# Will this change to a Trainium2 kernel pass its check?

The kernel runs 3 model parts in a row (f5, fnetb, gmlpl) on the 8 cores of one Trainium2 chip. It is written with Tile and Bass and kept as a source tree under src/, which a build step joins into one file. The check builds it, runs it in the instruction-level simulator with the race detector on, and compares the outputs with a reference. The source before the change passes.

## The change

~~~diff
--- a/src/common/norms.py
+++ b/src/common/norms.py
@@ -20,20 +20,14 @@
         rstd(self.env, self.mv[:, 1:2], self.mv[:, 1:2], self.eps)
     def center(self, out, src):
         self.nc.vector.tensor_scalar(out, src, self.mv[:, 0:1], self.mv[:, 1:2], ALU.subtract, ALU.mult)
-    def spread(self, rows, packed):
-        n, width = 128 // self.G, packed.shape[1]
-        for g in (2, 0, 3, 1) if self.G == 4 else range(self.G):
-            copy = self.nc.vector.tensor_copy if g < self.G // 2 else self.nc.scalar.copy
-            copy(rows[:, width * g:width * g + width], packed[n * g:n * g + n, :])
-    def apply(self, src, gain, bias, tmp, out=None, rows=None):
+    def apply(self, src, gain, bias, tmp, out):
         self.nc.vector.scalar_tensor_tensor(tmp, src, self.mv[:, 0:1], gain, ALU.subtract, ALU.mult)
-        if out is not None:
-            self.nc.vector.scalar_tensor_tensor(out, tmp, self.mv[:, 1:2], bias, ALU.mult, ALU.add)
-            return
-        n, width = 128 // self.G, tmp.shape[1]
-        for g in range(self.G):
-            at = slice(n * g, n * g + n)
-            self.nc.vector.scalar_tensor_tensor(rows[:, width * g:width * g + width], tmp[at], self.mv[at, 1:2], bias[at], ALU.mult, ALU.add)
+        self.nc.vector.scalar_tensor_tensor(out, tmp, self.mv[:, 1:2], bias, ALU.mult, ALU.add)
+def spread(nc, rows, groups, pieces=None, act=(2,)):
+    n, w = 128 // groups, rows.shape[1] // groups
+    for g in pieces or range(1, groups):
+        copy = nc.scalar.copy if g in act else nc.vector.tensor_copy
+        copy(rows[0:n, w * g:w * g + w], rows[n * g:n * g + n, 0:w])
 def rstd(env, out, var, eps):
     env.nc.vector.tensor_scalar(out, var, eps, None, ALU.add)
     env.nc.gpsimd.tensor_tensor(out, out, env.consts.minus_half[0:out.shape[0], 0:out.shape[1]], ALU.pow)
--- a/src/common/packed.py
+++ b/src/common/packed.py
@@ -26,8 +26,8 @@
     return mm
 def two(first, second, n_k):
     return lambda k, col, width: (first if k < n_k else second)(k % n_k, col, width)
-def row_picks(ident, src, rows, lo, width):
-    return [(ident[0:src.shape[0], rows.start:rows.stop], src[:, lo:lo + width], 0, width)]
+def row_picks(ident, src, rows, lo, width, n=64):
+    return [(ident[0:n, rows.start:rows.stop], src[0:n, lo:lo + width], 0, width)]
 def picks(ident, src, n, w, rows, lo, width):
     out, at = [], lo
     while at < lo + width:
--- a/src/f5/attention.py
+++ b/src/f5/attention.py
@@ -5,14 +5,15 @@
 from src.f5 import config as C
 UNITS = [(h, g) for g in (1, 2, 0) for h in range(2)]
 BUSY = {4: 0, 5: 1, 6: 2}
-def cols(g, q):
-    return slice(256 * g + q, 256 * g + 256, 2)
+LAST_LATE = 3
+def cols(q):
+    return slice(q, 256, 2)
 class Attention:
     def __init__(self, env, q, k, v, values):
         self.env, self.nc, self.q, self.k, self.v, self.values = env, env.nc, q, k, v, values
         self.neg, self.rec = env.sb("neg_m", [128, 12]), env.sb("rec", [128, 2, 2, 1], F32)
         self.p = [env.sb(f"p{h}", [128, 6, C.T]) for h in range(2)]
-        self.out = {g.name: env.sb(f"mix_{g.name}", [128, g.slots, 128]) for g in (C.LATE, C.EARLY)}
+        self.out = {g: env.sb(f"mix{g}", [128, 2, 128]) for g in range(3)}
         self.s_ps = [env.ps(f"s_ps{i}", 2 * i, (128, 2, 512)) for i in range(2)]
         self.e_ps = [env.ps(f"e_ps{i}", 4 + i, (128, 2, 256)) for i in range(2)]
         self.m_ps, self.o_ps = env.ps("m_ps", 6, (1, 2, 128)), env.ps("o_ps", 7)
@@ -23,7 +24,7 @@
         (h, g), ps = UNITS[unit], self.s_ps[j]
         s.need("pe", self.free.get(f"s{j}"))
         for u in range(2):
-            mm = self.nc.tensor.matmul(ps[:, u, 0:384], self.q[h][:, cols(g, j)], self.k[h][:, 384 * u:384 * u + 384], start=True, stop=True)
+            mm = self.nc.tensor.matmul(ps[:, u, 0:384], self.q[h][g][:, cols(j)], self.k[h][:, 384 * u:384 * u + 384], start=True, stop=True)
         s.need("dve", s.mark("pe", mm))
         at = 2 * unit + j
         red = self.nc.vector.tensor_reduce(self.neg[:, at:at + 1], ps[:, :, 0:384], mybir.AxisListType.XY, ALU.max, negate=True)
@@ -34,7 +35,7 @@
         for j in range(2):
             mm = self.nc.tensor.matmul(self.m_ps[:, j, :], self.neg[:, 2 * unit + j:2 * unit + j + 1], self.env.consts.ident[:], start=True, stop=True)
         s.need("act", s.mark("pe", mm))
-        row = self.q[h][64:65, 256 * g:256 * g + 256].rearrange("a (p q) -> a q p", q=2)
+        row = self.q[h][g][64:65, :].rearrange("a (p q) -> a q p", q=2)
         self.free["m"] = self.rowed[unit] = s.mark("act", self.nc.scalar.copy(row, self.m_ps[:]))
     def weights(self, s, unit, tiles):
         h, g = UNITS[unit]
@@ -45,7 +46,7 @@
             s.need("pe", self.rowed[unit], self.free.get(f"e{b}"))
             for j in range(2):
                 r = slice(128 * (i + j), 128 * (i + j) + 128)
-                mm = self.nc.tensor.matmul(self.e_ps[b][:, j, :], self.k[h][:, r], self.q[h][:, tokens], start=True, stop=True)
+                mm = self.nc.tensor.matmul(self.e_ps[b][:, j, :], self.k[h][:, r], self.q[h][g][:], start=True, stop=True)
             s.need("act", s.mark("pe", mm))
             exp = self.nc.scalar.activation(self.p[h][:, i:i + 2, tokens], self.e_ps[b][:], ACT.Exp, scale=0.125)
             self.free[f"e{b}"] = self.weighed[unit] = s.mark("act", exp)
@@ -54,21 +55,24 @@
         s.need("pe", self.weighed[unit], self.valued, self.free.get("o"))
         for j in range(2):
             for i in range(6):
-                mm = self.nc.tensor.matmul(ps[:, j, h, :], self.p[h][:, i, cols(g, j)], self.v[:, i, h, :], start=i == 0, stop=i == 5)
+                mm = self.nc.tensor.matmul(ps[:, j, h, :], self.p[h][:, i, 256 * g:256 * g + 256][:, cols(j)], self.v[:, i, h, :], start=i == 0, stop=i == 5)
         self.multiplied[unit] = s.mark("pe", mm)
     def finish(self, s, unit, out):
         ps = self.o_ps[:, 0:260].rearrange("p (q h e) -> p q h e", q=2, h=2)
         s.need("dve", self.multiplied[unit])
         s.need("dve", s.mark("dve", self.nc.vector.reciprocal(self.rec[:], ps[:, :, :, 64:65])))
         rec = self.rec[:].to_broadcast([128, 2, 2, 64])
-        div = self.nc.vector.tensor_tensor(out.rearrange("p q (h e) -> p q h e", h=2), ps[:, :, :, 0:64], rec, ALU.mult)
+        div = self.nc.vector.tensor_tensor(out[:].rearrange("p q (h e) -> p q h e", h=2), ps[:, :, :, 0:64], rec, ALU.mult)
         self.free["o"] = s.mark("dve", div)
-        return self.free["o"]
-    def run(self, extras):
-        slots = {1: self.out["late"][:, 0:2], 2: self.out["late"][:, 2:4], 0: self.out["early"][:, 0:2]}
-        extras, used = extras
-        tiles = [*self.q, *self.k, self.v, self.neg, self.rec, *self.p, *self.e_ps, self.m_ps, self.o_ps,
-                 "ident", "zeros", *self.values.tiles(), *used]
+        s.ready(self.free["o"], out)
+    def close(self, s, unit):
+        self.product(s, unit)
+        h, g = UNITS[unit]
+        if h == 1:
+            self.finish(s, unit, self.out[g])
+    def run(self):
+        tiles = [*(t for head in self.q for t in head), *self.k, self.v, self.neg, self.rec, *self.p, *self.e_ps, self.m_ps, self.o_ps,
+                 "ident", "zeros", *self.values.tiles()]
         with Section(self.env, "attention", tiles) as s:
             for j in range(2):
                 self.maximum(s, 0, j)
@@ -86,6 +90,8 @@
                     self.free["o"] = self.valued = s.mark("act", take())
                 if unit < 4:
                     self.maximum(s, unit + 2, 0)
+                if unit == LAST_LATE + 1:
+                    self.close(s, LAST_LATE)
                 if unit < 5:
                     self.append(s, unit + 1)
                 if unit < 6:
@@ -94,18 +100,11 @@
                     self.maximum(s, unit + 2, 1)
                 else:
                     s.need("pe", self.free["s0"], self.free["s1"])
-                    if unit in extras:
-                        self.free["s0"] = extras[unit](s, self.s_ps[0])
                     mm = fill(self.env, BUSY[unit], self.s_ps[1][:, 0, :])
                 if unit == 6:
                     s.ready(s.mark("pe", mm), *self.s_ps)
                     s.ready(self.free["s0"], *self.s_ps)
-                if unit >= 1:
-                    self.product(s, unit - 1)
-                if unit >= 1 and UNITS[unit - 1][0] == 1:
-                    g = UNITS[unit - 1][1]
-                    token = self.finish(s, unit - 1, slots[g])
-                    if g != 1:
-                        s.ready(token, self.out["late" if g else "early"])
+                if unit >= 1 and unit - 1 != LAST_LATE:
+                    self.close(s, unit - 1)
         return self.out
 
--- a/src/f5/block.py
+++ b/src/f5/block.py
@@ -7,16 +7,13 @@
     x = env.sb(f"x_{group.name}", [128, group.W])
     env.stream.load(x, own_rows(x, env.ins["f5_x"], group.first, group.n_sets, env.pid, group.G))
     return x
-def turned_mix(env, group, got, banks):
-    nc = env.nc
-    mixT = env.sb(f"mixT_{group.name}", [128, 8, group.rows])
-    for g in range(group.n_sets):
-        ps = env.ps(f"got_ps{g}_{group.name}", banks[g], (128, 2, 128), BF)
-        for q in range(2):
-            landed = nc.tensor.transpose(ps[:, q, :], got[:, 2 * g + q, :], env.consts.ident[:])
-        out = mixT[:, :, 32 * g:32 * g + 32].rearrange("e r (p q) -> e q r p", q=2)
-        (nc.scalar.copy if g or group is C.EARLY else nc.vector.tensor_copy)(out, ps[:].rearrange("e q (r p) -> e q r p", r=8))
-    return mixT, landed
+def turn_mix(env, group, g, got, mixT, bank):
+    nc, ps = env.nc, env.ps(f"got_ps{g}_{group.name}", bank, (128, 2, 128), BF)
+    for q in range(2):
+        landed = nc.tensor.transpose(ps[:, q, :], got[:, q, :], env.consts.ident[:])
+    out = mixT[:, :, 32 * g:32 * g + 32].rearrange("e r (p q) -> e q r p", q=2)
+    (nc.scalar.copy if g or group is C.EARLY else nc.vector.tensor_copy)(out, ps[:].rearrange("e q (r p) -> e q r p", r=8))
+    return landed
 def modulated(nc, group, scale, shift):
     n, nb = group.rows, group.W // 128
     def take(engine, j, out, turned):
@@ -28,21 +25,25 @@
                 last = nc.vector.tensor_scalar(out[:, at], turned[:, at], scale[:, kt:kt + 1], shift[:, kt:kt + 1], ALU.mult, ALU.add)
         return last
     return take
-def run(env, group, got, x, gates, columns, w, banks, keep_warm, busy, meanwhile=lambda: None):
+def run(env, group, got, x, gates, columns, w, banks, before, busy, meanwhile):
     nc, n, W, name = env.nc, group.rows, group.W, group.name
-    ps = env.ps(f"o_ps_{name}", banks[2])
-    packed.bias_first(nc, ps, group.G, W, W, w["bo"])
-    mixT, landed = turned_mix(env, group, got, banks)
-    if group is C.LATE:
-        env.stream.hold(landed)
+    mixT = env.sb(f"mixT_{name}", [128, 8, n])
+    for g, mine in enumerate(got):
+        landed = turn_mix(env, group, g, mine, mixT, banks[g])
+        if mine is got[-1]:
+            ps = env.ps(f"o_ps_{name}", banks[2])
+            packed.bias_first(nc, ps, group.G, W, W, w["bo"])
+        if group is C.LATE and mine is got[-1]:
+            env.stream.hold(landed)
+        yield
     packed.rows_by_weight(nc, ps, group.G, W, W, lambda k: mixT[:, k, :], w["wo"], 8, opens=False)
     yield
     tmp, x1 = env.fp(f"tmp_{name}", [128, W]), env.fp(f"x1_{name}", [128, W])
     nc.vector.tensor_tensor(tmp[:], ps[:, 0:W], gates[0][:], ALU.mult)
     nc.vector.tensor_tensor(x1[:], tmp[:], x[:], ALU.add)
     yield
-    warm(env, 2 if group is C.LATE else 0)
-    norm = norms.Norm(env, f"ln_{name}", group.G, C.EPS, banks[0], keep_warm)
+    warm(env, before)
+    norm = norms.Norm(env, f"ln_{name}", group.G, C.EPS, banks[0])
     norm.measure(x1[:])
     meanwhile()
     norm.root()
@@ -58,18 +59,19 @@
     ps = core.down_ps
     yield
     nc.vector.tensor_tensor(tmp[:], ps[:, 0:W], gates[1][:], ALU.mult)
-    y = env.sb(f"y_{name}", [n, 1024])
-    for lo, hi in ((0, 512), (512, 768), (768, 1024)):
-        for g in range(lo // W, -(-hi // W)):
-            a, b = max(lo, W * g), min(hi, W * g + W)
-            at, c = slice(n * g, n * g + n), slice(a - W * g, b - W * g)
-            nc.vector.tensor_tensor(y[:, a:b], tmp[at, c], x1[at, c], ALU.add)
-        if lo == 512:
+    y = env.sb(f"y_{name}", [128, 1024])
+    nc.vector.tensor_tensor(y[:, 0:W], tmp[:], x1[:], ALU.add)
+    for lo, hi in ((W, 768), (768, 1024)):
+        while lo < hi:
+            g, c = divmod(lo, W)
+            size = min(W - c, hi - lo)
+            nc.vector.tensor_copy(y[0:n, lo:lo + size], y[n * g:n * g + n, c:c + size])
+            lo += size
+        if hi == 768:
             yield y
     return y
-def store(env, group, every, first, width):
-    for g in range(group.n_sets):
-        lo = 256 * (group.first + g)
-        rows = env.outs[0][lo:lo + 256, first:first + width].rearrange("(p q) c -> p q c", q=2)
-        env.nc.sync.dma_start(rows, every[:, 2 * g:2 * g + 2, 0:width])
+def store(env, sets, first, width):
+    for g, every in sets.items():
+        rows = env.outs[0][256 * g:256 * g + 256, first:first + width].rearrange("(p q) c -> p q c", q=2)
+        env.nc.sync.dma_start(rows, every)
 
--- a/src/f5/config.py
+++ b/src/f5/config.py
@@ -21,15 +21,15 @@
 WUP = Blocks("wup", 8, HID, 1, "f5_mod", "f5_early")
 WDOWN = Blocks("wdown", 16, D, 4, ["f5_front", "f5_sent", "f5_sent", "f5_sent"], "f5_early")
 WEIGHTS = [WO, WUP, WDOWN]
-BUFFERS = {"mod_rows": ([32, 512], F32), "mod_rest": ([32, 2, 512], F32), "got_late": ([128, 4, 128], BF), "got_early": ([128, 2, 128], BF),
-           "y_late_all": ([128, 4, 768], BF)}
+BUFFERS = {"mod_rows": ([32, 512], F32), "mod_rest": ([32, 2, 512], F32), **{f"got{g}": ([128, 2, 128], BF) for g in range(3)},
+           **{f"y{g}_all": ([128, 2, 768], BF) for g in (2, 1)}}
 REST_BUFFERS = {"y_early_all": ([128, 2, 1024], BF), "y_late_end": ([128, 4, 256], BF)}
 PLAN = [
     ("condr", 256, "start", "f5_front"), ("cond_t", 512, "start", "f5_front"), ("cond_s", 512, "start", "f5_front"),
     ("cond_c", 32, "start", "f5_qkv"), ("bmod", 2048, "start", "f5_qkv"), ("mod_mine", 2048, "start", "f5_front"),
     ("mod_mine_b", 4096, "f5_mod", "f5_qkv"), ("vT0", 768, "f5_qkv", "f5_att"), ("vT1", 768, "f5_qkv", "f5_att"), ("mod_rows", 2048, "start", "f5_qkv"), ("mod_rest", 4096, "start", "f5_ffn"),
     ("mod_c", 64, "f5_mod", "f5_qkv"), ("mod1", 32, "f5_mod", "f5_qkv"), ("mod0", 32, "f5_mod", "f5_qkv"),
-    ("mod_c2", 64, "f5_att", "f5_att"), ("mod_scale", 32, "f5_att", "f5_early"), ("mod_shift", 32, "f5_att", "f5_early"),
+    ("mod_c2", 64, "f5_att", "f5_out"), ("mod_scale", 32, "f5_att", "f5_early"), ("mod_shift", 32, "f5_att", "f5_early"),
     ("x_st0", 64, "start", "f5_qkv"), ("x_st1", 64, "start", "f5_qkv"), ("x_mv0", 32, "start", "f5_qkv"), ("x_mv1", 32, "start", "f5_qkv"),
     ("xhat0", 2048, "x0", "f5_mod"), ("xhat1", 2048, "x0", "f5_mod"), ("xT0", 6144, "x0", "f5_att"), ("xT1", 6144, "x0", "f5_att"),
     ("bqkv", 768, "start", "f5_qkv"), ("c_q", 32, "f5_mod", "f5_qkv"), ("c_k", 32, "f5_mod", "f5_qkv"), ("c_v", 32, "f5_mod", "f5_att"),
@@ -37,20 +37,21 @@
     ("rope_f", 1536, "start", "f5_qkv"), ("cosT", 1536, "f5_mod", "f5_qkv"), ("sinT", 1536, "f5_mod", "f5_qkv"),
     ("rope_c0", 768, "f5_qkv", "f5_qkv"), ("rope_c1", 768, "f5_qkv", "f5_qkv"),
     ("rope_s0", 768, "f5_qkv", "f5_qkv"), ("rope_s1", 768, "f5_qkv", "f5_qkv"),
-    ("q_a0", 1536, "x1", "f5_att"), ("q_a1", 1536, "x1", "f5_att"),
+    *((f"q_a{_h}{_g}", 512, "x1", "f5_att") for _h in range(2) for _g in range(3)),
     ("k_a0", 1536, "x1", "f5_att"), ("k_a1", 1536, "x1", "f5_att"),
     ("v_a", 1568, "x1", "f5_att"), ("neg_m", 32, "f5_att", "f5_att"),
     ("p0", 9216, "f5_att", "f5_att"), ("p1", 9216, "f5_att", "f5_att"), ("rec", 64, "f5_att", "f5_att"),
-    ("y_late_all", 6144, "start", "fn1_mix"), ("y_late_end", 2048, "fn1_mix", "gm_in"), ("y_early_all", 4096, "fn1_mix", "gm_in"),
+    ("y1_all", 3072, "start", "fn1_mix"), ("y2_all", 3072, "start", "fn1_mix"), ("y_late_end", 2048, "fn1_mix", "gm_in"), ("y_early_all", 4096, "fn1_mix", "gm_in"),
 ]
 for _g, _b in ((LATE, "f5_ffn"), (EARLY, "f5_early")):
     _n, _w = _g.name, _g.W
     PLAN += [(f"gate_a_{_n}", 4 * _w, "f5_att", _b), (f"gate_f_{_n}", 4 * _w, "f5_att", _b), (f"x_{_n}", 2 * _w, "f5_mod" if _g is LATE else "start", _b),
-             (f"mix_{_n}", 256 * _g.slots, "f5_att", "f5_out"), (f"got_{_n}", 256 * _g.slots, "start", "f5_out"),
              (f"mixT_{_n}", 16 * _g.rows, "f5_out", "f5_out"), (f"tmp_{_n}", 4 * _w, "f5_out", _b),
              (f"x1_{_n}", 4 * _w, "f5_out", _b), (f"h_{_n}", 2 * _w, "f5_out", _b),
              (f"y_{_n}", 2048, "f5_ffn", "gm_in")]
     PLAN += norms.plan(f"ln_{_n}", _g.G, "f5_out", _b) + ffn.plan(_n, _w, 2 * _w, "f5_out", _b)
+for _g in range(3):
+    PLAN += [(f"mix{_g}", 512, "f5_att", "f5_out"), (f"got{_g}", 512, "start", "f5_out")]
 PLAN += [(f"x{_i}", 2048, "start" if _i < 2 else "x0", "f5_mod") for _i in range(6)]
 PLAN += [(f"wmod{_m}", 2048, "start" if _m < 2 else "x0", "f5_mod" if _m < 2 else "f5_qkv") for _m in range(6)]
 PLAN += [(f"w{_n}", 2048, "x0", "f5_qkv") for _n in "kqv"] + [(f"w{_n}_m", 2048, "f5_qkv", "f5_att") for _n in "kqv"]
--- a/src/f5/layer.py
+++ b/src/f5/layer.py
@@ -56,43 +56,49 @@
         env.enter(name)
     rest = modulation.Rest(env, sc, w["wmod"], w["bmod"])
     k1 = projection.begin(wk, 384, 768)
+    rest.take(env)
     projection.end(k0, ck, k)
     wq = qkv.scale(env, "q", g1, 8)
     cq = qkv.column(env, "q", w["bqkv"], m0, 1)
     q1 = projection.begin(wq, 256, 512)
     projection.end(k1, ck, k)
     wv = qkv.scale(env, "v", g1, 8)
-    values = qkv.Values(env, xT, v, wv, qkv.column(env, "v", w["bqkv"], m0, 1))
+    values = qkv.Values(env, xT, v, wv, qkv.column(env, "v", w["bqkv"], m0, 3))
     values.first(2)
     q2 = projection.begin(wq, 512, 768)
     projection.end(q1, cq, q)
-    rest.take(env)
+    rest = rest.send(env, ex)
     q0 = projection.begin(wq, 0, 256)
     projection.end(q2, cq, q)
     projection.end(q0, cq, q)
-    return Attention(env, *heads, values), rest.send(env, ex)
+    return Attention(env, *heads, values), rest
 def run(env, ex):
     w = env.w
     heads = qkv.open_heads(env)
     attention, rest = head(env, ex, heads)
     env.enter("f5_att")
     gmlpl_tables.mask(env, w["gm_pos"][0])
-    side = modulation.Late(env, rest, C.LATE)
-    mixed = attention.run(side.extras())
-    columns = (side.scale, side.shift, side.scale, side.shift)
-    got = {"late": ex.scatter("got_late", mixed["late"][:])}
+    mixed = attention.run()
+    got = {g: ex.scatter(f"got{g}", mixed[g][:]) for g in (1, 2)}
     env.stream.hold(ex.cc.last_trigger)
     env.enter("f5_sent")
-    got["early"] = ex.scatter("got_early", mixed["early"][:])
-    gates = {"late": [side.gate], "early": []}
+    got[0] = ex.scatter("got0", mixed[0][:])
+    side = modulation.Late(env, rest, 3)
+    columns, gates = (side.scale, side.shift, side.scale, side.shift), {"late": [], "early": []}
     def spread(group, which, name, bank):
         gates[group.name].append(modulation.spread(env, rest, group, which, name, bank))
-    late = block.run(env, C.LATE, got["late"], w["own_late"], gates["late"], columns, w, (0, 1, 2, 3, 3, 7), 2, 4,
-                     lambda: spread(C.LATE, 5, "gate_f", 5))
-    early = block.run(env, C.EARLY, got["early"], w["own_early"], gates["early"], columns, w, (4, 5, 6, 6, 6, 0), 4, 3)
+    late = block.run(env, C.LATE, [got[1], got[2]], w["own_late"], gates["late"], columns, w, (0, 1, 2, 3, 3, 7), 3, 4,
+                     lambda: (next(early), warm(env, 2)))
+    early = block.run(env, C.EARLY, [got[0]], w["own_early"], gates["early"], columns, w, (4, 5, 6, 6, 6, 0), 0, 3, lambda: warm(env, 6))
+    next(late)
+    warm(env, 1, 5)
+    next(late)
+    spread(C.LATE, 2, "gate_a", 4)
     next(late)
     env.enter("f5_out")
+    side.finish()
     next(early)
+    spread(C.LATE, 5, "gate_f", 5)
     next(late)
     next(late)
     env.enter("f5_norm")
@@ -103,7 +109,7 @@
     spread(C.EARLY, 5, "gate_f", 2)
     warm(env, 9, 1)
     y_late = next(late)
-    every = ex.gather_rows("y_late_all", y_late[:, 0:768], (0, 1))
+    every = {s: ex.gather_rows(f"y{1 + s}_all", y_late[32 * s:32 * s + 32, 0:768]) for s in (1, 0)}
     run_to_end(late)
     for _ in range(2):
         next(early)
@@ -112,14 +118,13 @@
         fnetb_tables.columns(env, sub, 1 + sub)
     fnetb_tables.affine(env, 0, "a", (4, 5))
     w["pos"] = gmlpl_tables.token_weights(env, *w["gm_pos"])
-    warm(env, 9, 3)
     return every, y_late, early
 def send_rest(ex, y_late, y_early):
-    ex.gather_rows("y_early_all", y_early[:], (0,))
+    ex.gather_rows("y_early_all", y_early[0:32, :])
     ex.gather_rows("y_late_end", y_late[:, 768:1024], (0, 1))
 def store_late(env, every):
-    block.store(env, C.LATE, every, 0, 768)
+    block.store(env, {1 + s: every[s][:] for s in (0, 1)}, 0, 768)
 def store_rest(env, ex):
-    block.store(env, C.LATE, ex["y_late_end"], 768, 256)
-    block.store(env, C.EARLY, ex["y_early_all"], 0, 1024)
+    block.store(env, {1 + s: ex["y_late_end"][:, 2 * s:2 * s + 2, :] for s in (0, 1)}, 768, 256)
+    block.store(env, {0: ex["y_early_all"][:]}, 0, 1024)
 
--- a/src/f5/modulation.py
+++ b/src/f5/modulation.py
@@ -82,22 +82,14 @@
     nc.vector.tensor_copy(m0[:].rearrange("p (h k) -> p h k", h=2), vector(both, 0))
     return g1, m0
 class Late:
-    def __init__(self, env, rest, group):
-        self.env, self.rest, self.group = env, rest, group
-        self.both, self.scale, self.shift = env.fp("mod_c2", [128, 4, 4]), env.fp("mod_scale", [128, 8]), env.fp("mod_shift", [128, 8])
-        self.gate = env.fp(f"gate_a_{group.name}", [128, group.W])
-    def extras(self):
-        return {4: self.spread, 5: self.columns}, [self.rest, self.both, self.scale, self.shift, self.gate, "eye", "sum4_b"]
-    def columns(self, s, ps):
-        nc = self.env.nc
-        mm, reduce = columns(self.env, ps[:, 1, 0:128].rearrange("p (k r) -> p k r", k=4), self.both, self.rest[:, 0, :])
-        s.need("dve", s.mark("pe", mm))
-        s.need("dve", s.mark("dve", reduce()))
-        s.mark("dve", nc.vector.tensor_scalar(self.scale[:].rearrange("p (h k) -> p h k", h=2), vector(self.both, 1), 1.0, None, ALU.add))
-        return s.mark("dve", nc.vector.tensor_copy(self.shift[:].rearrange("p (h k) -> p h k", h=2), vector(self.both, 0)))
-    def spread(self, s, ps):
-        s.need("dve", s.mark("pe", spread_matmuls(self.env, ps[:, 0, :], self.rest, self.group, 2)))
-        return s.mark("dve", self.env.nc.vector.tensor_copy(self.gate[:], ps[:, 0, 0:self.group.W]))
+    def __init__(self, env, rest, bank):
+        self.env, self.both = env, env.fp("mod_c2", [128, 4, 4])
+        self.scale, self.shift = env.fp("mod_scale", [128, 8]), env.fp("mod_shift", [128, 8])
+        self.reduce = columns(env, env.ps("mod_c2_ps", bank, (128, 4, 32))[:], self.both, rest[:, 0, :])[1]
+    def finish(self):
+        self.reduce()
+        self.env.nc.vector.tensor_scalar(self.scale[:].rearrange("p (h k) -> p h k", h=2), vector(self.both, 1), 1.0, None, ALU.add)
+        self.env.nc.vector.tensor_copy(self.shift[:].rearrange("p (h k) -> p h k", h=2), vector(self.both, 0))
 def spread_matmuls(env, ps, rest, group, which):
     n, w = group.rows, group.W
     for i, part in enumerate(pair(rest)):
--- a/src/f5/qkv.py
+++ b/src/f5/qkv.py
@@ -24,12 +24,12 @@
     nc.scalar.copy(col[:], ps[:])
     return col
 def open_heads(env):
-    q, k = [[env.sb(f"{name}_a{h}", [128, C.T]) for h in range(2)] for name in "qk"]
-    return q, k, env.sb("v_a", [128, 6, 2, 65])
+    q = [[env.sb(f"q_a{h}{g}", [128, 256]) for g in range(3)] for h in range(2)]
+    return q, [env.sb(f"k_a{h}", [128, C.T]) for h in range(2)], env.sb("v_a", [128, 6, 2, 65])
 def fill(env, heads):
     q, k, v = heads
     env.nc.vector.memset(v[:, :, :, 64:65], 1.0)
-    for tile in (*k, *q):
+    for tile in (*k, *(t for head in q for t in head)):
         env.nc.gpsimd.memset(tile[64:128, :], 0.0)
 def row_of_ones(env, k):
     for lo in (0, 384):
@@ -72,14 +72,15 @@
                 nc.tensor.matmul(ps[:, at - lo:at - lo + size], w[:, k, :], self.xT[u][:, k, first:first + size], start=k == 0, stop=k == 7)
             at += size
         return i, ps, lo, hi
-    def end(self, begun, col, heads):
+    def end(self, begun, col, out):
         i, ps, lo, hi = begun
-        nc, n, out = self.nc, hi - lo, self.env.ps(f"rot_ps{i}", (7, 1)[i])
+        nc, n, ps2 = self.nc, hi - lo, self.env.ps(f"rot_ps{i}", (7, 1)[i])
         parts = [self.env.sb(f"rope_{name}{i}", [128, 384]) for name in "cs"]
         for part, table in zip(parts, self.tables):
             nc.vector.scalar_tensor_tensor(part[:, 0:n], ps[:, 0:n], col[:], table[:, lo:hi], ALU.add, ALU.mult)
-        nc.tensor.matmul(out[:, 0:n], self.env.consts.ident[:], parts[0][:, 0:n], start=True, stop=False)
-        nc.tensor.matmul(out[:, 0:n], self.rope[:, 0:128], parts[1][:, 0:n], start=False, stop=True)
+        nc.tensor.matmul(ps2[:, 0:n], self.env.consts.ident[:], parts[0][:, 0:n], start=True, stop=False)
+        nc.tensor.matmul(ps2[:, 0:n], self.rope[:, 0:128], parts[1][:, 0:n], start=False, stop=True)
         for h in range(2):
-            nc.scalar.copy(heads[h][0:64, lo:hi], out[64 * h:64 * h + 64, 0:n])
+            rows = out[h][lo // 256][0:64, :] if isinstance(out[h], list) else out[h][0:64, lo:hi]
+            nc.scalar.copy(rows, ps2[64 * h:64 * h + 64, 0:n])
 
--- a/src/fnetb/config.py
+++ b/src/fnetb/config.py
@@ -19,7 +19,7 @@
 FIRST_BUFFERS |= {f"m0_got{g}q{q}": ([128, D], BF) for g in (1, 0) for q in range(2)}
 LAST_BUFFERS |= {f"m1_got{g}q{q}": ([128, D], BF) for g in (1, 0) for q in range(2)}
 PLAN = [
-    ("ct_rows", 1024, "f5_mod", "f5_ffn"), ("st_rows", 1024, "f5_mod", "f5_ffn"), ("ct", 1024, "f5_out", "fn1_mix"), ("landed", 32, "fn0_mix", "fn1_mix"),
+    ("ct_rows", 1024, "f5_mod", "f5_ffn"), ("st_rows", 1024, "f5_mod", "f5_ffn"), ("ct", 1024, "f5_out", "fn1_mix"), ("landed", 32, "fn0_mix", "gm_mix"),
     ("bup_c0", 32, "f5_ffn", "f5_early"), ("bup_c1", 32, "f5_ffn", "gm_mix"),
     ("x_next", 1536, "fn0_ffn", "fn1_mix"),
 ]
@@ -34,7 +34,7 @@
                  (f"{_t}_hidT", 1536, _a, _b), *((f"{_t}_part{_q}", 1536, _a, _b) for _q in range(2)), (f"{_t}_tmp", 768, _a, _b)]
         PLAN += norms.plan(f"ln_b{_s}{_g}", 4, _a, _b)
 for _g in range(2):
-    PLAN += [(f"x1_all{_g}", 3072, "start", "fn1_mix"), (f"fn0{_g}_out", 384, "fn0_ffn", "f5_early"), (f"fn1{_g}_out", 384, "fn1_ffn", "end"), (f"y1_rows{_g}", 1536, "fn1_ffn", "end"), (f"y1_all{_g}", 3072, "fn1_mix", "end")]
+    PLAN += [(f"x1_all{_g}", 3072, "start", "fn1_mix"), (f"fn0{_g}_rows", 1536, "fn0_ffn", "f5_early"), (f"fn1{_g}_rows", 1536, "fn1_ffn", "end"), (f"y1_all{_g}", 3072, "fn1_mix", "end")]
 for _w in WEIGHTS:
     PLAN += _w.plan()
 
--- a/src/fnetb/ffn.py
+++ b/src/fnetb/ffn.py
@@ -18,17 +18,19 @@
     norm = norms.Norm(env, f"ln_b{sub}{g}", 4, C.EPS, banks[1], keep_warm, before)
     norm.measure(ps[:, 0:W])
     norm.root()
-    tmp, out = env.fp(f"{tag}_tmp", [128, W]), env.sb(f"{tag}_out", [128, W]) if sub else None
-    rows = None if sub else env.x_next[32 * g:32 * g + 32, :]
-    norm.apply(ps[:, 0:W], w[f"gb{sub}"][:], w[f"bb{sub}"][:], tmp[:], out and out[:], rows)
+    rows = env.sb(f"{tag}_rows", [128, C.D])
+    norm.apply(ps[:, 0:W], w[f"gb{sub}"][:], w[f"bb{sub}"][:], env.fp(f"{tag}_tmp", [128, W])[:], rows[:, 0:W])
     if sub == 0:
-        yield ex.gather_rows(f"x1_all{g}", rows)
+        norms.spread(nc, rows, 4)
+        every = ex.gather_rows(f"x1_all{g}", rows[0:32, :])
+        nc.scalar.copy(env.x_next[32 * g:32 * g + 32, :], rows[0:32, :])
+        yield every
     else:
-        yield out
-        result = env.sb(f"y1_rows{g}", [32, C.D])
-        for c in range(4):
-            nc.scalar.copy(result[:, W * c:W * c + W], out[32 * c:32 * c + 32, :])
-        ex.gather_rows(f"y1_all{g}", result[:])
+        yield rows
+        norms.spread(nc, rows, 4, (1, 2), (1, 2))
+        yield
+        norms.spread(nc, rows, 4, (3,), (3,))
+        ex.gather_rows(f"y1_all{g}", rows[0:32, :])
 def store(env, ex, g):
     (env.nc.sync if g else env.nc.scalar).dma_start(env.outs[1][256 * g:256 * g + 256, :].rearrange("(p q) c -> p q c", q=2), ex[f"y1_all{g}"][:])
 
--- a/src/fnetb/layer.py
+++ b/src/fnetb/layer.py
@@ -8,16 +8,17 @@
     *C.WUP[0].entries("fnetb_w_m0up"), *C.WDOWN[0].entries("fnetb_w_m0down"),
     *C.WUP[1].entries("fnetb_w_m1up"), *C.WDOWN[1].entries("fnetb_w_m1down"),
 ]
+def landed(env, values):
+    return env.nc.scalar.copy(env.sb("landed", [1, 8])[:], values)
 def resume(env, tiles, stage):
-    landed = env.sb("landed", [1, 8])
-    env.stream.hold(env.nc.scalar.copy(landed[:], tiles[-1][0:1, 0, 0:8]))
+    env.stream.hold(landed(env, tiles[-1][0:1, 0, 0:8]))
     env.enter(stage)
-def first(env, ex, every, tiles, own, meanwhile):
+def first(env, ex, every, tiles, own, begun, meanwhile):
     resume(env, tiles, "fn0_mix")
-    x1 = mixing.run(env, 0, every, tiles, own)
+    x1 = mixing.run(env, 0, every, tiles, own, begun)
     env.enter("fn0_ffn")
     env.x_next = env.sb("x_next", [64, C.D])
-    one, two = ffn.run(env, ex, 0, 1, x1, (0, 1, 2, 3, 4), keep_warm=11, before=2), ffn.run(env, ex, 0, 0, x1, (5, 6, 0, 1, 5), keep_warm=4, before=2)
+    one, two = ffn.run(env, ex, 0, 1, x1, (0, 1, 2, 3, 4), keep_warm=7, before=2), ffn.run(env, ex, 0, 0, x1, (5, 6, 0, 1, 5), keep_warm=4, before=2)
     next(one)
     next(two)
     meanwhile[0]()
--- a/src/fnetb/mixing.py
+++ b/src/fnetb/mixing.py
@@ -41,7 +41,8 @@
     norm = norms.Norm(env, f"ln_a{sub}", 2, C.EPS, 3, 6, 2)
     norm.measure(ps[:, 0:C.W])
     norm.root()
-    x1 = env.sb(f"m_rows{sub}", [64, C.D])
-    norm.apply(ps[:, 0:C.W], w[f"ga{sub}"][:], w[f"ba{sub}"][:], env.fp(f"fn_tmp{sub}", [128, C.W])[:], rows=x1)
+    x1 = env.sb(f"m_rows{sub}", [128, C.D])
+    norm.apply(ps[:, 0:C.W], w[f"ga{sub}"][:], w[f"ba{sub}"][:], env.fp(f"fn_tmp{sub}", [128, C.W])[:], x1[:, 0:C.W])
+    norms.spread(env.nc, x1, C.G)
     return x1
 
--- a/src/gmlpl/config.py
+++ b/src/gmlpl/config.py
@@ -14,7 +14,7 @@
     ("wpos", 1024, "f5_mod", "gm_mix"), ("wposT", 1024, "f5_ffn", "gm_out"), ("bpos", 512, "f5_mod", "gm_mix"),
     ("gm_gain", 32, "fn0_ffn", "gm_in"), ("gm_bias", 32, "fn0_ffn", "gm_in"), ("side_b", 1536, "fn1_ffn", "gm_in"),
     ("gate_b", 32, "fn1_ffn", "gm_mix"), ("wside_m", 4608, "f5_early", "gm_in"), ("wgate_m", 4608, "fn1_ffn", "gm_in"), ("g_s", 768, "fn1_ffn", "gm_mix"),
-    ("b_s", 768, "fn1_ffn", "gm_mix"), ("h_rows", 1536, "fn1_ffn", "gm_in"), ("h_hat", 384, "fn1_ffn", "gm_in"),
+    ("b_s", 768, "fn1_ffn", "gm_mix"), ("h_rows", 1536, "fn1_ffn", "gm_in"),
     ("h_all", 3072, "fn1_mix", "gm_in"), ("gm_xT", 3072, "gm_in", "gm_in"), ("side", 1536, "gm_in", "gm_mix"),
     ("side_st", 64, "gm_in", "gm_mix"), ("side_row", 512, "gm_in", "gm_mix"), ("side_got", 512, "fn1_mix", "gm_mix"),
     ("side_ev", 384, "gm_in", "gm_mix"), ("side_mv", 32, "gm_in", "gm_mix"), ("side_rs", 32, "gm_in", "gm_mix"), ("side_tmp", 1536, "gm_mix", "gm_mix"),
--- a/src/gmlpl/enter.py
+++ b/src/gmlpl/enter.py
@@ -16,9 +16,8 @@
     norm = norms.Norm(env, "ln_in", 4, C.EPS, 1, 4)
     norm.measure(ps[:, 0:256])
     norm.root()
-    h = env.sb("h_rows", [32, C.INPUT])
-    hat = env.sb("h_hat", [128, 192])
-    norm.center(hat[:], y1[:])
-    norm.spread(h, hat)
-    return ex.gather_rows("h_all", h[:])
+    h = env.sb("h_rows", [128, C.INPUT])
+    norm.center(h[:, 0:192], y1[:, 0:192])
+    norms.spread(env.nc, h, 4)
+    return ex.gather_rows("h_all", h[0:32, :])
 
--- a/src/gmlpl/layer.py
+++ b/src/gmlpl/layer.py
@@ -12,7 +12,7 @@
     every = enter.run(env, ex, y1)
     yield
     env.enter("gm_in")
-    b = split.Split(env, "gm", 6, (0, 1, 2, 3))
+    b = split.Split(env, "gm", 6, (0, 1, 2, 3, 4))
     side, row = spatial.side_columns(env, b, every, folded.w["side"], folded.rows)
     got = ex.gather("side_got", row[:], "R s t -> S (R s) t")
     yield
--- a/src/gmlpl/spatial.py
+++ b/src/gmlpl/spatial.py
@@ -7,13 +7,13 @@
     nc, k = env.nc, env.consts
     side, st = env.sb("side", [128, 2, C.MINE]), env.fp("side_st", [128, 2, 6])
     row = env.fp("side_row", [12, 128])
-    b.open_banks()
+    b.open_banks(5)
     with Section(env, "side", [b.xT, every, side, st, wside, bside, "ident", "ones", "eye", "zeros"]) as s:
-        tokens, taken = b.turn(s, every), []
         banks = [b.bank(s) for q in range(2)]
         for ps, i in banks:
             for part in range(2):
                 packed.full(nc, ps[:, 0:C.MINE], k.ones[0:1, 0:128], bside[:, part, :], part == 0, False)
+        tokens, taken = b.turn(s, every), []
         for q, (ps, i) in enumerate(banks):
             for j in range(6):
                 if j % 2 == 0:
--- a/src/schedule.py
+++ b/src/schedule.py
@@ -27,8 +27,11 @@
                 env.enter("x0")
                 every, late, early = f5.run(env, ex)
                 fillers = (lambda: (next(early), fnetb_tables.affine(env, 0, "b", (2, 3)),
-                                    fnetb_tables.affine(env, 1, "a", (2, 3)), warm(env, 8)), lambda: env.enter("f5_early"))
-                x = fnetb.first(env, ex, lambda s: every[:, s, :], [every], late, fillers)
+                                    fnetb_tables.affine(env, 1, "a", (2, 3)), warm(env, 2)), lambda: env.enter("f5_early"))
+                slot = lambda s: every[s // 2][:, s % 2, :]
+                begun = mixing.begin(env, 0, slot, every[1])
+                warm(env, 2, 3)
+                x = fnetb.first(env, ex, slot, [every[1], every[0]], late, begun, fillers)
                 early = run_to_end(early)
                 env.w["folded"] = gmlpl_tables.Folded(env, 1)
                 env.w["folded"].fold("side", env.w["gm_side"][0])
@@ -57,14 +60,17 @@
     gm = gmlpl.run(env, ex, y1)
     next(gm)
     next(cold)
-    warm(env, 13, 4)
+    warm(env, 3, 4)
     f5.send_rest(ex, late, early)
     next(gm)
-    next(hot, None)
+    next(hot)
     next(cold)
     next(gm)
+    next(cold)
+    f5.store_rest(env, ex)
+    fnetb.landed(env, ex["side_got"][0:1, 0:8])
+    next(hot, None)
     next(cold, None)
-    f5.store_rest(env, ex)
     next(gm)
     for g in (1, 0):
         fnetb.store_set(env, ex, g)
~~~

## Review

The diff renames buffers, moves lifetimes in the PLAN lists and splits modulation.Late, which is now made in f5_sent and finished in f5_out. This look starts from the first hunk of src/f5/config.py: which stages do the weight blocks, the buffers and mod_c2 live in, and how are those lifetimes written?

~~~text
$ cat -n src/f5/config.py | sed -n '1,62p'
1	from src.common import ffn, norms
2	from src.common.cores import EIGHT
3	from src.common.env import BF, F32
4	from src.common.stream import Blocks
5	T, D, HID, HEADS, DH = 768, 1024, 2048, 2, 64
6	EPS = 1e-6
7	SHARDS = {
8	    "f5_cond": (None, EIGHT), "f5_w_mod": (EIGHT, None),
9	    "f5_w_q": (None, EIGHT), "f5_w_k": (None, EIGHT), "f5_w_v": (None, EIGHT),
10	    "f5_b_q": (EIGHT,), "f5_b_k": (EIGHT,), "f5_b_v": (EIGHT,),
11	}
12	class Group:
13	    def __init__(self, name, first, n_sets):
14	        self.name, self.first, self.n_sets = name, first, n_sets
15	        self.slots = 2 * n_sets
16	        self.rows = 32 * n_sets
17	        self.G = 128 // self.rows
18	        self.W = D // self.G
19	LATE, EARLY = Group("late", 1, 2), Group("early", 0, 1)
20	WO = Blocks("wo", 8, D, 4, "f5_mod", "f5_out")
21	WUP = Blocks("wup", 8, HID, 1, "f5_mod", "f5_early")
22	WDOWN = Blocks("wdown", 16, D, 4, ["f5_front", "f5_sent", "f5_sent", "f5_sent"], "f5_early")
23	WEIGHTS = [WO, WUP, WDOWN]
24	BUFFERS = {"mod_rows": ([32, 512], F32), "mod_rest": ([32, 2, 512], F32), "got_late": ([128, 4, 128], BF), "got_early": ([128, 2, 128], BF),
25	           "y_late_all": ([128, 4, 768], BF)}
26	REST_BUFFERS = {"y_early_all": ([128, 2, 1024], BF), "y_late_end": ([128, 4, 256], BF)}
27	PLAN = [
28	    ("condr", 256, "start", "f5_front"), ("cond_t", 512, "start", "f5_front"), ("cond_s", 512, "start", "f5_front"),
29	    ("cond_c", 32, "start", "f5_qkv"), ("bmod", 2048, "start", "f5_qkv"), ("mod_mine", 2048, "start", "f5_front"),
30	    ("mod_mine_b", 4096, "f5_mod", "f5_qkv"), ("vT0", 768, "f5_qkv", "f5_att"), ("vT1", 768, "f5_qkv", "f5_att"), ("mod_rows", 2048, "start", "f5_qkv"), ("mod_rest", 4096, "start", "f5_ffn"),
31	    ("mod_c", 64, "f5_mod", "f5_qkv"), ("mod1", 32, "f5_mod", "f5_qkv"), ("mod0", 32, "f5_mod", "f5_qkv"),
32	    ("mod_c2", 64, "f5_att", "f5_att"), ("mod_scale", 32, "f5_att", "f5_early"), ("mod_shift", 32, "f5_att", "f5_early"),
33	    ("x_st0", 64, "start", "f5_qkv"), ("x_st1", 64, "start", "f5_qkv"), ("x_mv0", 32, "start", "f5_qkv"), ("x_mv1", 32, "start", "f5_qkv"),
34	    ("xhat0", 2048, "x0", "f5_mod"), ("xhat1", 2048, "x0", "f5_mod"), ("xT0", 6144, "x0", "f5_att"), ("xT1", 6144, "x0", "f5_att"),
35	    ("bqkv", 768, "start", "f5_qkv"), ("c_q", 32, "f5_mod", "f5_qkv"), ("c_k", 32, "f5_mod", "f5_qkv"), ("c_v", 32, "f5_mod", "f5_att"),
36	    ("cs", 768, "start", "f5_qkv"), ("csT", 1536, "f5_mod", "f5_qkv"), ("rope", 768, "f5_mod", "f5_qkv"),
37	    ("rope_f", 1536, "start", "f5_qkv"), ("cosT", 1536, "f5_mod", "f5_qkv"), ("sinT", 1536, "f5_mod", "f5_qkv"),
38	    ("rope_c0", 768, "f5_qkv", "f5_qkv"), ("rope_c1", 768, "f5_qkv", "f5_qkv"),
39	    ("rope_s0", 768, "f5_qkv", "f5_qkv"), ("rope_s1", 768, "f5_qkv", "f5_qkv"),
40	    ("q_a0", 1536, "x1", "f5_att"), ("q_a1", 1536, "x1", "f5_att"),
41	    ("k_a0", 1536, "x1", "f5_att"), ("k_a1", 1536, "x1", "f5_att"),
42	    ("v_a", 1568, "x1", "f5_att"), ("neg_m", 32, "f5_att", "f5_att"),
43	    ("p0", 9216, "f5_att", "f5_att"), ("p1", 9216, "f5_att", "f5_att"), ("rec", 64, "f5_att", "f5_att"),
44	    ("y_late_all", 6144, "start", "fn1_mix"), ("y_late_end", 2048, "fn1_mix", "gm_in"), ("y_early_all", 4096, "fn1_mix", "gm_in"),
45	]
46	for _g, _b in ((LATE, "f5_ffn"), (EARLY, "f5_early")):
47	    _n, _w = _g.name, _g.W
48	    PLAN += [(f"gate_a_{_n}", 4 * _w, "f5_att", _b), (f"gate_f_{_n}", 4 * _w, "f5_att", _b), (f"x_{_n}", 2 * _w, "f5_mod" if _g is LATE else "start", _b),
49	             (f"mix_{_n}", 256 * _g.slots, "f5_att", "f5_out"), (f"got_{_n}", 256 * _g.slots, "start", "f5_out"),
50	             (f"mixT_{_n}", 16 * _g.rows, "f5_out", "f5_out"), (f"tmp_{_n}", 4 * _w, "f5_out", _b),
51	             (f"x1_{_n}", 4 * _w, "f5_out", _b), (f"h_{_n}", 2 * _w, "f5_out", _b),
52	             (f"y_{_n}", 2048, "f5_ffn", "gm_in")]
53	    PLAN += norms.plan(f"ln_{_n}", _g.G, "f5_out", _b) + ffn.plan(_n, _w, 2 * _w, "f5_out", _b)
54	PLAN += [(f"x{_i}", 2048, "start" if _i < 2 else "x0", "f5_mod") for _i in range(6)]
55	PLAN += [(f"wmod{_m}", 2048, "start" if _m < 2 else "x0", "f5_mod" if _m < 2 else "f5_qkv") for _m in range(6)]
56	PLAN += [(f"w{_n}", 2048, "x0", "f5_qkv") for _n in "kqv"] + [(f"w{_n}_m", 2048, "f5_qkv", "f5_att") for _n in "kqv"]
57	for _w in WEIGHTS:
58	    PLAN += _w.plan()
~~~

PLAN entries are name, bytes, first stage and last stage; mod_c2 lies in f5_att only, mod_rest lives until f5_ffn, the late gates until f5_ffn. The diff also lengthens landed in src/fnetb/config.py. What weights and buffers does that file place, and in which stages?

~~~text
$ cat -n src/fnetb/config.py | sed -n '1,41p'
1	from src.common import norms
2	from src.common.cores import EIGHT
3	from src.common.env import BF
4	from src.common.stream import Blocks
5	T, D, HID, MINE = 512, 768, 3072, 384
6	EPS = 1e-6
7	ROWS, G, W = 64, 2, 384
8	SHARDS = {}
9	for _s in range(2):
10	    SHARDS |= {f"fnetb_w_m{_s}up": (None, EIGHT), f"fnetb_b_m{_s}up": (EIGHT,), f"fnetb_w_m{_s}down": (EIGHT, None)}
11	COS_D = Blocks("cd", 6, D, 3, "f5_out", "fn1_mix")
12	SIN_D = Blocks("sd", 6, D, 3, "f5_out", "fn1_mix")
13	WUP = [Blocks(f"wup{s}", 6, MINE, 6, ("fn0_mix", "fn0_rest")[s], ("f5_early", "gm_mix")[s]) for s in range(2)]
14	WDOWN = [Blocks(f"wdown{s}", 3, D, 3, ("fn0_mix", "fn1_mix")[s], ("f5_early", "gm_mix")[s]) for s in range(2)]
15	WEIGHTS = [COS_D, SIN_D, *WUP, *WDOWN]
16	GATHERED = [128, 2, D], BF
17	FIRST_BUFFERS = {f"{name}{g}": GATHERED for g in (1, 0) for name in ("m0_all", "x1_all")}
18	LAST_BUFFERS = {f"{name}{g}": GATHERED for g in (1, 0) for name in ("m1_all", "y1_all")}
19	FIRST_BUFFERS |= {f"m0_got{g}q{q}": ([128, D], BF) for g in (1, 0) for q in range(2)}
20	LAST_BUFFERS |= {f"m1_got{g}q{q}": ([128, D], BF) for g in (1, 0) for q in range(2)}
21	PLAN = [
22	    ("ct_rows", 1024, "f5_mod", "f5_ffn"), ("st_rows", 1024, "f5_mod", "f5_ffn"), ("ct", 1024, "f5_out", "fn1_mix"), ("landed", 32, "fn0_mix", "fn1_mix"),
23	    ("bup_c0", 32, "f5_ffn", "f5_early"), ("bup_c1", 32, "f5_ffn", "gm_mix"),
24	    ("x_next", 1536, "fn0_ffn", "fn1_mix"),
25	]
26	for _s, _m, _end in ((0, "fn0_mix", "f5_early"), (1, "fn1_mix", "gm_mix")):
27	    PLAN += [(f"uT{_s}", 1536, _m, _m), (f"fn_tmp{_s}", 1536, _m, _m), (f"m_rows{_s}", 1536, _m, _end), (f"m_out{_s}", 768, _m, _m)] + norms.plan(f"ln_a{_s}", G, _m, _m)
28	    PLAN += [(f"{_k}_a{_s}", 768, ("f5_ffn", "fn0_ffn")[_s], _m) for _k in "gb"] + [(f"{_k}_b{_s}", 384, ("fn0_ffn", "fn1_ffn")[_s], _end) for _k in "gb"]
29	    for _g in (1, 0):
30	        _a, _b = (("fn0_ffn", "f5_early"), ("fn1_ffn", "gm_mix" if _g == 0 else "fn1_ffn"))[_s]
31	        _first = "start" if _s == 0 else "fn1_mix"
32	        _t = f"fn{_s}{_g}"
33	        PLAN += [(f"m{_s}_all{_g}", 3072, _first, _b), *((f"m{_s}_got{_g}q{_q}", 1536, _first, _b) for _q in range(2)), (f"{_t}_xT", 3072, _a, _b),
34	                 (f"{_t}_hidT", 1536, _a, _b), *((f"{_t}_part{_q}", 1536, _a, _b) for _q in range(2)), (f"{_t}_tmp", 768, _a, _b)]
35	        PLAN += norms.plan(f"ln_b{_s}{_g}", 4, _a, _b)
36	for _g in range(2):
37	    PLAN += [(f"x1_all{_g}", 3072, "start", "fn1_mix"), (f"fn0{_g}_out", 384, "fn0_ffn", "f5_early"), (f"fn1{_g}_out", 384, "fn1_ffn", "end"), (f"y1_rows{_g}", 1536, "fn1_ffn", "end"), (f"y1_all{_g}", 3072, "fn1_mix", "end")]
38	for _w in WEIGHTS:
39	    PLAN += _w.plan()
~~~

The first hunks move lifetimes, so the stage order and the placing rule matter. Where in src/ are PLAN lists placed into SBUF, stages entered and streams held?

~~~text
$ grep -rnE 'STAGES|PLAN\b|def (enter|hold|place|sb|fp|ps|load|ready|need|mark|gather_rows|scatter|warm|fill|columns|begin)\b|class ' src
src/gmlpl/config.py:13:PLAN = [
src/gmlpl/config.py:26:    PLAN += _w.plan()
src/gmlpl/tables.py:31:class Folded:
src/schedule.py:11:STAGES = ["start", "x0", "x1", "f5_mod", "f5_front", "f5_qkv", "f5_att", "f5_sent", "f5_out", "f5_norm", "f5_ffn",
src/schedule.py:15:    plan = consts.PLAN + f5_config.PLAN + fnetb_config.PLAN + gmlpl_config.PLAN
src/schedule.py:17:        env = Env(tc, ins, outs, Arena(sbuf, psum, plan, STAGES, LIMIT))
src/common/warm.py:2:def warm(env, n, bank=BANK):
src/common/warm.py:5:def fill(env, n, ps):
src/common/section.py:3:class Section:
src/common/section.py:36:    def mark(self, engine, instruction):
src/common/section.py:40:    def need(self, engine, *tokens):
src/common/section.py:51:    def ready(self, token, *tiles):
src/common/arena.py:41:class Arena:
src/common/split.py:5:class Split:
src/common/stream.py:16:class Stream:
src/common/stream.py:21:    def load(self, tile, pieces, engine=None, run=None):
src/common/stream.py:34:    def hold(self, ins):
src/common/stream.py:43:class Row:
src/common/stream.py:50:class Blocks:
src/common/stream.py:63:    def load(self, env, src, stage=None, engine=None, tiles=None):
src/common/consts.py:6:PLAN = [
src/common/consts.py:23:class Consts:
src/common/env.py:4:class Env:
src/common/env.py:10:    def enter(self, stage):
src/common/env.py:14:    def sb(self, name, shape, dtype=BF):
src/common/env.py:16:    def fp(self, name, shape):
src/common/env.py:18:    def ps(self, name, bank, shape=(128, 512), dtype=F32):
src/common/ffn.py:8:class Ffn:
src/common/exchange.py:3:class Round:
src/common/exchange.py:17:    def gather_rows(self, name, rows, sets=(0,)):
src/common/exchange.py:21:    def scatter(self, name, in_):
src/common/norms.py:3:class Norm:
src/fnetb/mixing.py:6:def begin(env, sub, every, tile):
src/fnetb/config.py:21:PLAN = [
src/fnetb/config.py:27:    PLAN += [(f"uT{_s}", 1536, _m, _m), (f"fn_tmp{_s}", 1536, _m, _m), (f"m_rows{_s}", 1536, _m, _end), (f"m_out{_s}", 768, _m, _m)] + norms.plan(f"ln_a{_s}", G, _m, _m)
src/fnetb/config.py:28:    PLAN += [(f"{_k}_a{_s}", 768, ("f5_ffn", "fn0_ffn")[_s], _m) for _k in "gb"] + [(f"{_k}_b{_s}", 384, ("fn0_ffn", "fn1_ffn")[_s], _end) for _k in "gb"]
src/fnetb/config.py:33:        PLAN += [(f"m{_s}_all{_g}", 3072, _first, _b), *((f"m{_s}_got{_g}q{_q}", 1536, _first, _b) for _q in range(2)), (f"{_t}_xT", 3072, _a, _b),
src/fnetb/config.py:35:        PLAN += norms.plan(f"ln_b{_s}{_g}", 4, _a, _b)
src/fnetb/config.py:37:    PLAN += [(f"x1_all{_g}", 3072, "start", "fn1_mix"), (f"fn0{_g}_out", 384, "fn0_ffn", "f5_early"), (f"fn1{_g}_out", 384, "fn1_ffn", "end"), (f"y1_rows{_g}", 1536, "fn1_ffn", "end"), (f"y1_all{_g}", 3072, "fn1_mix", "end")]
src/fnetb/config.py:39:    PLAN += _w.plan()
(67 lines in all)
~~~

COS_D and SIN_D (src/fnetb/config.py lines 11 and 12) start in f5_out, the stage into which mod_c2 now reaches. The grep shows Arena at src/common/arena.py line 41. How does the arena assign offsets, and does it order a new tile after a dead one or a stage?

~~~text
$ cat -n src/common/arena.py | sed -n '1,80p'
1	import random
2	from concourse import mybir
3	ALIGN = 32
4	BANK = 2048
5	SEEDS = 60
6	def haste(placed, at, size, a, b):
7	    cost = 0
8	    for lo, hi, x, y in placed:
9	        if lo < at + size and at < hi:
10	            gap = a - y if y < a else x - b
11	            cost += {1: 8, 2: 3, 3: 1}.get(gap, 0)
12	    return cost
13	def fit(plan, stages, order, limit):
14	    placed, out, total = [], {}, 0
15	    for i in order:
16	        name, size, first, last = plan[i]
17	        a, b = stages.index(first), stages.index(last)
18	        size, at = -(-size // ALIGN) * ALIGN, 0
19	        for lo, hi, x, y in sorted(placed):
20	            if x <= b and a <= y and lo < at + size and at < hi:
21	                at = hi
22	        if at + size > limit:
23	            return None
24	        total += haste(placed, at, size, a, b)
25	        placed.append((at, at + size, a, b))
26	        out[name] = at
27	    return total, out
28	def solve(plan, stages, limit):
29	    assert len({e[0] for e in plan}) == len(plan), "two entries share a name"
30	    assert all(stages.index(a) <= stages.index(b) for _, _, a, b in plan), "an entry ends before it starts"
31	    fits = []
32	    for seed in range(SEEDS):
33	        rnd = random.Random(seed)
34	        weight = [e[1] * (1 + (0.5 * rnd.random() if seed else 0)) for e in plan]
35	        fits.append(fit(plan, stages, sorted(range(len(plan)), key=lambda i: -weight[i]), limit))
36	    fits = [f for f in fits if f]
37	    assert fits, f"no fit within {limit}; bytes per stage: {peaks(plan, stages)}"
38	    return min(fits, key=lambda f: f[0])[1]
39	def peaks(plan, stages):
40	    return {s: sum(size for _, size, a, b in plan if stages.index(a) <= i <= stages.index(b)) for i, s in enumerate(stages)}
41	class Arena:
42	    def __init__(self, sbuf, psum, plan, stages, limit):
43	        self.sbuf, self.psum = sbuf, psum
44	        self.offsets = solve(plan, stages, limit)
45	        self.sizes = {name: size for name, size, _, _ in plan}
46	    def tile(self, name, shape, dtype):
47	        words = 1
48	        for n in shape[1:]:
49	            words *= n
50	        size = words * mybir.dt.size(dtype)
51	        assert size <= self.sizes[name], f"{name}: {size} bytes, {self.sizes[name]} planned"
52	        return self.sbuf.tile(shape, dtype, name=name, offset=self.offsets[name])
53	    def bank(self, name, first, shape=(128, 512), dtype=mybir.dt.float32):
54	        return self.psum.tile(list(shape), dtype, name=name, offset=first * BANK)
~~~

The arena keeps tiles whose stages overlap apart and chooses among the fits by a cost on short stage gaps; no order between old and new tile is set there; mod_c2 in f5_out cannot share bytes with cd or sd. The diff splits scatter and gather_rows, so Round, at src/common/exchange.py line 3, is next: how are buffers, sets and row slices handled?

~~~text
$ cat -n src/common/exchange.py | sed -n '1,60p'
1	from contextlib import contextmanager
2	from src.common.cores import ALL
3	class Round:
4	    def __init__(self, env, cc, buffers):
5	        self.env, self.cc, self.buffers = env, cc, buffers
6	        self.sems = dict(zip(buffers, cc.sems))
7	    def __getitem__(self, name):
8	        return self.buffers[name]
9	    def _send(self, name, transfers, how, sizes):
10	        buf = self.buffers[name]
11	        inc = sum(self.cc.remote_dma_broadcast_einops(out, in_, remote_sem=self.sems[name], sizes=sizes or None, **{how: pattern})
12	                  for out, in_, pattern in transfers)
13	        self.cc.wait_inc(self.sems[name], inc, acquire=[buf[:]])
14	        return buf
15	    def gather(self, name, in_, pattern, **sizes):
16	        return self._send(name, [(self.buffers[name][:], in_, pattern)], "repeat", sizes)
17	    def gather_rows(self, name, rows, sets=(0,)):
18	        buf = self.buffers[name]
19	        moves = [(buf[:, 2 * i:2 * i + 2, :], rows[32 * s:32 * s + 32, :], "R (p q) c -> S (R p) q c") for i, s in enumerate(sets)]
20	        return self._send(name, moves, "repeat", {"p": 16})
21	    def scatter(self, name, in_):
22	        flat = lambda t: t.rearrange("p a b -> p (a b)") if len(t.shape) == 3 else t
23	        return self._send(name, [(flat(self.buffers[name][:]), flat(in_), "R (S p) f -> S (R p) f")], "rearrange", {})
24	    def scatter_parts(self, name, parts):
25	        return [self.scatter(f"{name}q{q}", part[:]) for q, part in enumerate(parts)]
26	@contextmanager
27	def round_of(env, shapes):
28	    buffers = {name: env.sb(name, *spec) for name, spec in shapes.items()}
29	    with env.tc.collective(replica_groups=ALL, shared_outs=[b[:] for b in buffers.values()], sems=len(buffers)) as cc:
30	        yield Round(env, cc, buffers)
~~~

Each buffer has its own semaphore and gather_rows slices rows itself, so the split buffers keep one count each. The diff adds a call of mixing.begin for sub 0, with only every[1] as the tile. Does begin in src/fnetb/mixing.py read only sets of that tile, and which tiles and banks does it take?

~~~text
$ cat -n src/fnetb/mixing.py | sed -n '1,50p'
1	from src.common import norms, packed
2	from src.common.section import Section
3	from src.common.warm import warm
4	from src.fnetb import config as C
5	HALVES = ((0, 1, 2, 6, 7, 8), (3, 4, 5, 9, 10, 11))
6	def begin(env, sub, every, tile):
7	    ps, ct = [env.ps(f"u_ps{sub}{i}", i, (128, 3, 128)) for i in range(2)], env.w["ct"]
8	    with Section(env, f"mixing{sub}_1", [*ps, ct, tile]) as s:
9	        for half in range(2):
10	            for j in range(3):
11	                f = 128 * (3 * half + j)
12	                for slot in (2, 3):
13	                    mm = env.nc.tensor.matmul(ps[half][:, j, :], every(slot)[:, f:f + 128], ct[:, slot].rearrange("p h i -> p (h i)"), start=j == 0 and slot == 2, stop=False)
14	        s.mark("pe", mm)
15	    return ps
16	def products(env, sub, every, tiles, own, begun=None):
17	    nc, w, ident = env.nc, env.w, env.consts.ident
18	    uT, ps = env.sb(f"uT{sub}", [128, 6, 128]), begun or [env.ps(f"u_ps{sub}{i}", i, (128, 3, 128)) for i in range(2)]
19	    out, ready = env.ps(f"y_ps{sub}", 2), []
20	    with Section(env, f"mixing{sub}", [uT, *ps, out, w["ct"], w["cd"], w["sd"], own, *(tiles[1:] if begun else tiles), "ident"]) as s:
21	        for half in range(2):
22	            for j in range(3):
23	                f = 128 * (3 * half + j)
24	                slots = (0, 1) if begun else (2, 3, 0, 1)
25	                for slot in slots:
26	                    angles = w["ct"][:, slot].rearrange("p h i -> p (h i)")
27	                    mm = nc.tensor.matmul(ps[half][:, j, :], every(slot)[:, f:f + 128], angles, start=slot == 2, stop=slot == 1 and (j == 2 or not begun))
28	            engine, copy = (("act", nc.scalar.copy), ("dve", nc.vector.tensor_copy))[half]
29	            s.need(engine, s.mark("pe", mm))
30	            ready.append(s.mark(engine, copy(uT[:, 3 * half:3 * half + 3, :], ps[half][:])))
31	        lhs = lambda k: uT[:, k % 6, 64 * (k // 6):64 * (k // 6) + 64]
32	        residual = lambda g: packed.row_picks(ident, own, range(64), C.W * g, C.W)
33	        for half, ks in enumerate(HALVES):
34	            s.need("pe", ready[half])
35	            mm = packed.rows_by_weight(nc, out, C.G, C.W, C.W, lhs, packed.two(w["cd"], w["sd"], 6), 12, ks=ks,
36	                                       extra=residual if half else None, opens=not half, closes=bool(half))
37	        s.mark("pe", mm)
38	    return out
39	def run(env, sub, every, tiles, own, begun=None):
40	    ps, w = products(env, sub, every, tiles, own, begun), env.w
41	    norm = norms.Norm(env, f"ln_a{sub}", 2, C.EPS, 3, 6, 2)
42	    norm.measure(ps[:, 0:C.W])
43	    norm.root()
44	    x1 = env.sb(f"m_rows{sub}", [64, C.D])
45	    norm.apply(ps[:, 0:C.W], w[f"ga{sub}"][:], w[f"ba{sub}"][:], env.fp(f"fn_tmp{sub}", [128, C.W])[:], rows=x1)
46	    return x1
~~~

begin multiplies slots 2 and 3, which the new slot lambda takes from every[1], and products then waits for tiles[1:], which is every[0]; that ordering holds. The diff reorders src/schedule.py. Are mixing and fnetb named there, and in which order do gm, hot, cold, stages and sends run?

~~~text
$ cat -n src/schedule.py | sed -n '1,80p'
1	from src.common import consts
2	from src.common.arena import Arena
3	from src.common.env import Env
4	from src.common.exchange import round_of
5	from src.common.order import run as run_to_end
6	from src.common.stream import Stream
7	from src.common.warm import warm
8	from src.f5 import config as f5_config, layer as f5
9	from src.fnetb import config as fnetb_config, layer as fnetb, mixing, tables as fnetb_tables
10	from src.gmlpl import config as gmlpl_config, layer as gmlpl, tables as gmlpl_tables
11	STAGES = ["start", "x0", "x1", "f5_mod", "f5_front", "f5_qkv", "f5_att", "f5_sent", "f5_out", "f5_norm", "f5_ffn",
12	          "fn0_mix", "fn0_ffn", "fn0_rest", "f5_early", "fn1_mix", "fn1_ffn", "fn1_early", "gm_in", "gm_mix", "gm_out", "end"]
13	LIMIT = 212800
14	def run(tc, ins, outs):
15	    plan = consts.PLAN + f5_config.PLAN + fnetb_config.PLAN + gmlpl_config.PLAN
16	    with tc.sbuf_pool(name="sbuf", bufs=1) as sbuf, tc.psum_pool(name="psum", bufs=1) as psum:
17	        env = Env(tc, ins, outs, Arena(sbuf, psum, plan, STAGES, LIMIT))
18	        env.stream = Stream(env)
19	        biases, norms = {**f5.BIASES, **fnetb.BIASES, **gmlpl.BIASES}, {**fnetb.NORM_ROWS, **gmlpl.NORM_ROWS}
20	        rows = [("f5_mod", name, lambda env, n=name: env.stream.row(n, env.ins[biases[n]])) for name in biases]
21	        rows += [("f5_qkv", f"row_{name}", lambda env, n=name: env.stream.row(n, env.ins[norms[n]])) for name in norms]
22	        late = [("f5_front", "late consts", lambda env: env.consts.late(env))]
23	        env.loads = f5.HEAD + f5.loads(rows, fnetb.EARLY_LOADS + gmlpl.EARLY_LOADS) + late + fnetb.LOADS + gmlpl.LOADS
24	        with tc.manual_schedule():
25	            with round_of(env, {**f5_config.BUFFERS, **fnetb_config.FIRST_BUFFERS}) as ex:
26	                env.consts = consts.Consts(env, lambda: env.enter("start"))
27	                env.enter("x0")
28	                every, late, early = f5.run(env, ex)
29	                fillers = (lambda: (next(early), fnetb_tables.affine(env, 0, "b", (2, 3)),
30	                                    fnetb_tables.affine(env, 1, "a", (2, 3)), warm(env, 8)), lambda: env.enter("f5_early"))
31	                x = fnetb.first(env, ex, lambda s: every[:, s, :], [every], late, fillers)
32	                early = run_to_end(early)
33	                env.w["folded"] = gmlpl_tables.Folded(env, 1)
34	                env.w["folded"].fold("side", env.w["gm_side"][0])
35	                begun = mixing.begin(env, 1, x[0], x[1][0])
36	                warm(env, 5)
37	            with round_of(env, {**f5_config.REST_BUFFERS, **fnetb_config.LAST_BUFFERS, **gmlpl_config.BUFFERS}) as ex:
38	                fnetb.resume(env, x[1], "fn1_mix")
39	                f5.store_late(env, every)
40	                tail(env, ex, mixing.run(env, 1, *x, begun), late, early)
41	def tail(env, ex, x1, late, early):
42	    env.enter("fn1_ffn")
43	    hot, cold = fnetb.last(env, ex, 1, x1, (0, 1, 2, 3, 4)), fnetb.last(env, ex, 0, x1, (5, 6, 0, 1, 5))
44	    next(hot)
45	    next(cold)
46	    warm(env, 5)
47	    fnetb_tables.affine(env, 1, "b", (3, 4))
48	    gmlpl_tables.norms(env, (5, 6))
49	    env.w["folded"].fold("gate", env.w["gm_gate"][0])
50	    env.w["folded"].side_bias(*env.w["gm_side"], 3)
51	    warm(env, 4)
52	    env.w["folded"].gate_bias(*env.w["gm_gate"], 4)
53	    warm(env, 1)
54	    next(hot)
55	    next(cold)
56	    y1 = next(hot)
57	    gm = gmlpl.run(env, ex, y1)
58	    next(gm)
59	    next(cold)
60	    warm(env, 13, 4)
61	    f5.send_rest(ex, late, early)
62	    next(gm)
63	    next(hot, None)
64	    next(cold)
65	    next(gm)
66	    next(cold, None)
67	    f5.store_rest(env, ex)
68	    next(gm)
69	    for g in (1, 0):
70	        fnetb.store_set(env, ex, g)
71	    warm(env, 14)
72	    next(gm, None)
~~~

schedule.py imports mixing and fnetb, and gm, hot and cold are generators whose yields must match the new counts; that stays open. The gm hunk gives Split five banks and takes two before b.turn. In src/common/split.py, how are banks opened, rotated, freed and waited for?

~~~text
$ cat -n src/common/split.py | sed -n '1,70p'
1	from src.common import packed
2	from src.common.env import ACT, BF
3	from src.common.section import Section
4	T = 256
5	class Split:
6	    def __init__(self, env, tag, n_blocks, banks):
7	        self.env, self.nc, self.tag, self.n_blocks, self.banks = env, env.nc, tag, n_blocks, banks
8	        self.xT = env.sb(f"{tag}_xT", [128, n_blocks, 2, 128]) if n_blocks else None
9	    def open_banks(self, n=4):
10	        self.ps = [self.env.ps(f"{self.tag}_ps{i}", bank) for i, bank in enumerate(self.banks[:n])]
11	        self.free, self.used = [None] * n, 0
12	    def bank(self, s):
13	        i = self.used % len(self.ps)
14	        self.used += 1
15	        s.touch(self.ps[i])
16	        s.need("pe", self.free[i])
17	        return self.ps[i], i
18	    def turn(self, s, every):
19	        tokens, at = [], 0
20	        for part, engine in enumerate(("dve", "act", "dve")):
21	            n = -(-(self.n_blocks - at) // (3 - part))
22	            ps, i = self.bank(s)
23	            view = ps[:].bitcast(BF)[:, 0:n * 256].rearrange("p (k q t) -> p k q t", k=n, q=2)
24	            for k in range(n):
25	                for q in range(2):
26	                    lo = 128 * (at + k)
27	                    mm = self.nc.tensor.transpose(view[:, k, q, :], every[:, q, lo:lo + 128], self.env.consts.ident[:])
28	            s.need(engine, s.mark("pe", mm))
29	            copy = self.nc.scalar.copy if engine == "act" else self.nc.vector.tensor_copy
30	            self.free[i] = s.mark(engine, copy(self.xT[:, at:at + n], view))
31	            tokens.append(self.free[i])
32	            at += n
33	        return tokens
34	    def inner(self, s, out, w, n_k, bias, tokens, which=range(3)):
35	        last = []
36	        for c in which:
37	            ps, i = self.bank(s)
38	            for k in range(n_k):
39	                if k % 2 == 0:
40	                    s.need("pe", tokens[min(3 * k // n_k, 2)] if tokens else None)
41	                mm = self.nc.tensor.matmul(ps[:, 0:T], w(k, 128 * c, 128), self.xT[:, k].rearrange("p q t -> p (q t)"), start=k == 0, stop=k == n_k - 1)
42	            s.need("act", s.mark("pe", mm))
43	            self.free[i] = s.mark("act", self.nc.scalar.activation(out[:, c, :], ps[:, 0:T], ACT.Gelu_apprx_tanh, bias=bias[:, c:c + 1]))
44	            last.append(self.free[i])
45	        return last
46	    def partial(self, s, parts, zT, w, width, tokens):
47	        half, tokens = width // 2, [None] * (3 - len(tokens)) + tokens
48	        for q in range(2):
49	            for n in range(2):
50	                ps, i = self.bank(s)
51	                for c in range(3):
52	                    s.need("pe", tokens[c])
53	                    mm = packed.full(self.nc, ps[:, 0:half], zT[:, c, 128 * q:128 * q + 128], w(c, half * n, half), c == 0, c == 2)
54	                engine = ("dve", "act")[n]
55	                s.need(engine, s.mark("pe", mm))
56	                copy = self.nc.scalar.copy if n else self.nc.vector.tensor_copy
57	                self.free[i] = s.mark(engine, copy(parts[q][:, half * n:half * n + half], ps[:, 0:half]))
58	                s.ready(self.free[i], parts[q])
59	def block_in_steps(env, tag, every, wup, bup, wdown, width, banks):
60	    b = Split(env, tag, 6, banks)
61	    hidT, parts = env.sb(f"{tag}_hidT", [128, 3, T]), parts_of(env, tag, width)
62	    b.open_banks()
63	    with Section(env, f"{tag}_0", [b.xT, hidT, every, wup, bup, "ident"]) as s:
64	        b.inner(s, hidT, wup, 6, bup, b.turn(s, every), range(2))
65	    yield
66	    b.open_banks()
67	    with Section(env, f"{tag}_1", [b.xT, hidT, wup, bup, wdown]) as s:
68	        b.partial(s, parts, hidT, wdown, width, b.inner(s, hidT, wup, 6, bup, [], range(2, 3)))
69	    return parts
70	def parts_of(env, tag, width):
~~~

The turn in split.py uses three banks, so with two side banks the five opened banks are each used once before any wrap. The src/f5 hunks move column v to bank 3, mod_c2_ps to bank 3 and rest.take earlier. Which banks, yields, steps and stage entries stand in src/f5?

~~~text
$ grep -rnE 'env\.ps\(|next\(|yield|env\.enter\(|def (take|send)|banks\[|\.column\(|Rest\(' src/f5
src/f5/layer.py:27:    next(stage)
src/f5/layer.py:31:    next(stage)
src/f5/layer.py:33:    next(stage)
src/f5/layer.py:36:        env.enter(name)
src/f5/layer.py:39:    next(stage)
src/f5/layer.py:40:    next(tables)
src/f5/layer.py:42:    next(stage)
src/f5/layer.py:45:    next(stage)
src/f5/layer.py:51:    ck = qkv.column(env, "k", w["bqkv"], m0, 1)
src/f5/layer.py:54:    next(stage)
src/f5/layer.py:56:        env.enter(name)
src/f5/layer.py:57:    rest = modulation.Rest(env, sc, w["wmod"], w["bmod"])
src/f5/layer.py:61:    cq = qkv.column(env, "q", w["bqkv"], m0, 1)
src/f5/layer.py:65:    values = qkv.Values(env, xT, v, wv, qkv.column(env, "v", w["bqkv"], m0, 1))
src/f5/layer.py:78:    env.enter("f5_att")
src/f5/layer.py:85:    env.enter("f5_sent")
src/f5/layer.py:93:    next(late)
src/f5/layer.py:94:    env.enter("f5_out")
src/f5/layer.py:95:    next(early)
src/f5/layer.py:96:    next(late)
src/f5/layer.py:97:    next(late)
src/f5/layer.py:98:    env.enter("f5_norm")
src/f5/layer.py:99:    next(late)
src/f5/layer.py:101:    env.enter("f5_ffn")
src/f5/layer.py:105:    y_late = next(late)
src/f5/layer.py:109:        next(early)
src/f5/layer.py:117:def send_rest(ex, y_late, y_early):
src/f5/front.py:22:    ps = env.ps("x_t", 2 + i % 2, (128, 8, 128), BF)
src/f5/front.py:29:    yield
src/f5/front.py:34:        yield
src/f5/rope.py:22:    ps = env.ps("cs_t", 5, (64, 6, 128), BF)
src/f5/rope.py:28:    yield
src/f5/rope.py:32:            ps = env.ps(f"cs_{i}{u}", 4 + 2 * i + u)
src/f5/block.py:14:        ps = env.ps(f"got_ps{g}_{group.name}", banks[g], (128, 2, 128), BF)
src/f5/block.py:22:    def take(engine, j, out, turned):
src/f5/block.py:33:    ps = env.ps(f"o_ps_{name}", banks[2])
src/f5/block.py:39:    yield
src/f5/block.py:43:    yield
src/f5/block.py:45:    norm = norms.Norm(env, f"ln_{name}", group.G, C.EPS, banks[0], keep_warm)
src/f5/block.py:51:    yield
(58 lines in all)
~~~

Yields count out: layer.py lines 93 to 109 pull late five and early three times, the diff adds two late and one early pulls, matching the added yields. Which PSUM banks do Rest, columns, column and the projection take in src/f5?

~~~text
$ grep -rnE '\.ps\(|def (begin|first|column|columns|take|send|spread)|class (Rest|Values|Proj)|banks? = |% 2|\(3, 4|rest\b.*=|reduce' src/f5
src/f5/layer.py:57:    rest = modulation.Rest(env, sc, w["wmod"], w["bmod"])
src/f5/layer.py:77:    attention, rest = head(env, ex, heads)
src/f5/layer.py:88:    def spread(group, which, name, bank):
src/f5/layer.py:117:def send_rest(ex, y_late, y_early):
src/f5/front.py:11:    st = env.fp(f"x_st{i % 2}", [128, 2, 6])
src/f5/front.py:14:    mv = env.fp(f"x_mv{i % 2}", [128, 2])
src/f5/front.py:20:    xhat = env.sb(f"xhat{i % 2}", [128, C.D])
src/f5/front.py:22:    ps = env.ps("x_t", 2 + i % 2, (128, 8, 128), BF)
src/f5/rope.py:22:    ps = env.ps("cs_t", 5, (64, 6, 128), BF)
src/f5/rope.py:32:            ps = env.ps(f"cs_{i}{u}", 4 + 2 * i + u)
src/f5/block.py:14:        ps = env.ps(f"got_ps{g}_{group.name}", banks[g], (128, 2, 128), BF)
src/f5/block.py:22:    def take(engine, j, out, turned):
src/f5/block.py:33:    ps = env.ps(f"o_ps_{name}", banks[2])
src/f5/attention.py:16:        self.s_ps = [env.ps(f"s_ps{i}", 2 * i, (128, 2, 512)) for i in range(2)]
src/f5/attention.py:17:        self.e_ps = [env.ps(f"e_ps{i}", 4 + i, (128, 2, 256)) for i in range(2)]
src/f5/attention.py:18:        self.m_ps, self.o_ps = env.ps("m_ps", 6, (1, 2, 128)), env.ps("o_ps", 7)
src/f5/attention.py:29:        red = self.nc.vector.tensor_reduce(self.neg[:, at:at + 1], ps[:, :, 0:384], mybir.AxisListType.XY, ALU.max, negate=True)
src/f5/attention.py:43:            b = self.exps % 2
src/f5/qkv.py:19:def column(env, name, b, m0, bank):
src/f5/qkv.py:20:    nc, at, ps, col = env.nc, 128 * "qkv".index(name), env.ps(f"c_ps_{name}", bank, (128, 1)), env.fp(f"c_{name}", [128, 1])
src/f5/qkv.py:37:class Values:
src/f5/qkv.py:45:    def first(self, bank):
src/f5/qkv.py:46:        self.project(self.env.ps("v_ps", bank), 0)[1]()
src/f5/qkv.py:52:    def take_second(self, s):
src/f5/qkv.py:62:class Projection:
src/f5/qkv.py:65:    def begin(self, w, lo, hi):
src/f5/qkv.py:66:        i, self.n = self.n % 2, self.n + 1
src/f5/qkv.py:67:        nc, ps, at = self.nc, self.env.ps(f"qk_ps{i}", 5 + i), lo
src/f5/qkv.py:77:        nc, n, out = self.nc, hi - lo, self.env.ps(f"rot_ps{i}", (7, 1)[i])
src/f5/modulation.py:4:FIRST, COLUMNS, ROWS = (0, 1), (3, 4), (2, 5)
src/f5/modulation.py:23:    turned = env.ps("mod_t", 0, (128, 1))
src/f5/modulation.py:35:        self.ps, self.eighth = env.ps(name, bank), env.consts.eighth
src/f5/modulation.py:40:            self.nc.tensor.matmul(out, left(self.which[j // 2]), cut(right(j // 2), j % 2, self.turned), start=start, stop=not start)
src/f5/modulation.py:45:def first(env, product, sc, w):
src/f5/modulation.py:50:def send(ex, mine):
src/f5/modulation.py:52:class Rest:
src/f5/modulation.py:58:    def take(self, env):
src/f5/modulation.py:62:    def send(self, env, ex):
src/f5/modulation.py:69:def columns(env, ps, out, rows, turned=False):
src/f5/modulation.py:74:    return mm, lambda: nc.vector.tensor_reduce(out[:], ps.rearrange("p k (r j) -> p k j r", j=4), mybir.AxisListType.X, ALU.add)
(49 lines in all)
~~~

The grep gives banks 5 and 6 to qk_ps, 7 and 1 to rot_ps, but hides the banks of Rest (src/f5/modulation.py line 52). Does Rest still read its PSUM after take, when column v takes bank 3, and what does columns read that Late now postpones?

~~~text
$ cat -n src/f5/modulation.py | sed -n '28,107p'
28	def cut(tile, half, turned):
29	    if turned:
30	        return tile.rearrange("q (p h k) -> q h p k", p=128, h=2)[:, half]
31	    return tile[:, 512 * half:512 * half + 512]
32	class Product:
33	    def __init__(self, env, name, bank, which, turned=False):
34	        self.nc, self.which, self.turned = env.nc, which, turned
35	        self.ps, self.eighth = env.ps(name, bank), env.consts.eighth
36	    def add(self, left, right, start):
37	        for j in range(4):
38	            out = self.ps[32 * j:32 * j + 32, :]
39	            out = out.rearrange("q (p k) -> q p k", k=4) if self.turned else out
40	            self.nc.tensor.matmul(out, left(self.which[j // 2]), cut(right(j // 2), j % 2, self.turned), start=start, stop=not start)
41	    def bias(self, b):
42	        self.add(lambda m: self.eighth[:, m:m + 1].to_broadcast([6, 32]), lambda i: b[:], True)
43	    def weights(self, sc, w):
44	        self.add(lambda m: sc[:].to_broadcast([128, 32]), lambda i: w[self.which[i]][:], False)
45	def first(env, product, sc, w):
46	    product.weights(sc, w)
47	    mine = env.fp("mod_mine", [128, 512])
48	    env.nc.scalar.copy(mine[:], product.ps[:])
49	    return mine
50	def send(ex, mine):
51	    return ex.gather("mod_rows", mine[0:128:32, :], "R j c -> S (R j) c")
52	class Rest:
53	    def __init__(self, env, sc, w, b):
54	        self.products = [Product(env, f"mod_ps_{i}", (4, 0)[i], which) for i, which in enumerate((ROWS, COLUMNS))]
55	        for product in self.products:
56	            product.bias(b)
57	            product.weights(sc, w)
58	    def take(self, env):
59	        self.mine = env.fp("mod_mine_b", [128, 2, 512])
60	        env.nc.scalar.copy(pair(self.mine)[0], self.products[0].ps[:])
61	        env.nc.scalar.copy(self.mine[:, 0, :], self.products[1].ps[:])
62	    def send(self, env, ex):
63	        high, low = pair(self.mine)
64	        env.nc.vector.tensor_tensor(low, self.products[0].ps[:], high, ALU.subtract)
65	        return ex.gather("mod_rest", self.mine[0:128:32, :, :], "R j b c -> S (R j) b c")
66	def pair(tile):
67	    both = tile[:, 1, :].bitcast(BF)
68	    return both[:, 0:512], both[:, 512:1024]
69	def columns(env, ps, out, rows, turned=False):
70	    nc = env.nc
71	    for k in range(4):
72	        block = rows[:, k:512:4] if turned else rows[:, 128 * k:128 * k + 128]
73	        mm = nc.tensor.transpose(ps[:, k, :], block, env.consts.ident_f[0:32, 0:32])
74	    return mm, lambda: nc.vector.tensor_reduce(out[:], ps.rearrange("p k (r j) -> p k j r", j=4), mybir.AxisListType.X, ALU.add)
75	def vector(out, m):
76	    return out[:].rearrange("p k (m h) -> p m h k", m=2)[:, m]
77	def gain_and_shift(env, rows):
78	    nc, both = env.nc, env.fp("mod_c", [128, 4, 4])
79	    columns(env, env.ps("mod_c_ps", 1, (128, 4, 32))[:], both, rows[:], turned=True)[1]()
80	    g1, m0 = env.fp("mod1", [128, 8]), env.sb("mod0", [128, 8])
81	    nc.vector.tensor_scalar(g1[:].rearrange("p (h k) -> p h k", h=2), vector(both, 1), 1.0, None, ALU.add)
82	    nc.vector.tensor_copy(m0[:].rearrange("p (h k) -> p h k", h=2), vector(both, 0))
83	    return g1, m0
84	class Late:
85	    def __init__(self, env, rest, group):
86	        self.env, self.rest, self.group = env, rest, group
87	        self.both, self.scale, self.shift = env.fp("mod_c2", [128, 4, 4]), env.fp("mod_scale", [128, 8]), env.fp("mod_shift", [128, 8])
88	        self.gate = env.fp(f"gate_a_{group.name}", [128, group.W])
89	    def extras(self):
90	        return {4: self.spread, 5: self.columns}, [self.rest, self.both, self.scale, self.shift, self.gate, "eye", "sum4_b"]
91	    def columns(self, s, ps):
92	        nc = self.env.nc
93	        mm, reduce = columns(self.env, ps[:, 1, 0:128].rearrange("p (k r) -> p k r", k=4), self.both, self.rest[:, 0, :])
94	        s.need("dve", s.mark("pe", mm))
95	        s.need("dve", s.mark("dve", reduce()))
96	        s.mark("dve", nc.vector.tensor_scalar(self.scale[:].rearrange("p (h k) -> p h k", h=2), vector(self.both, 1), 1.0, None, ALU.add))
97	        return s.mark("dve", nc.vector.tensor_copy(self.shift[:].rearrange("p (h k) -> p h k", h=2), vector(self.both, 0)))
98	    def spread(self, s, ps):
99	        s.need("dve", s.mark("pe", spread_matmuls(self.env, ps[:, 0, :], self.rest, self.group, 2)))
100	        return s.mark("dve", self.env.nc.vector.tensor_copy(self.gate[:], ps[:, 0, 0:self.group.W]))
101	def spread_matmuls(env, ps, rest, group, which):
102	    n, w = group.rows, group.W
103	    for i, part in enumerate(pair(rest)):
104	        for g in range(group.G):
105	            half, at = divmod(w * g, 512)
106	            j = 2 * ROWS.index(which) + half
107	            mm = env.nc.tensor.matmul(ps[g * n:g * n + n, 0:w], env.consts.sum4_b[0:32, j:j + 1].to_broadcast([32, n]), part[:, at:at + w], start=i == 0, stop=i == 1)
~~~

Rest sits in banks 4 and 0, and send reads bank 4 after take, while column v takes bank 3; Late's columns reads ident_f, now one stage later. Still open: yields of fnetb, lifetime of ident_f, later bank use after five banks. Where in src/ do the yields, ident_f and the bank uses stand?

~~~text
$ grep -rnE 'yield|ident_f|"eye"|def last|ffn\.run|open_banks|\.bank\(s\)|b\.free|side_got|row_picks' src
src/gmlpl/config.py:12:BUFFERS = {"h_all": ([128, 2, INPUT], BF), "side_got": ([96, 128], F32), **{f"gm_gotq{q}": ([128, D], BF) for q in range(2)}, **{f"y2_all{h}": ([128, 2, D // 2], BF) for h in range(2)}}
src/gmlpl/config.py:19:    ("side_st", 64, "gm_in", "gm_mix"), ("side_row", 512, "gm_in", "gm_mix"), ("side_got", 512, "fn1_mix", "gm_mix"),
src/gmlpl/layer.py:13:    yield
src/gmlpl/layer.py:17:    got = ex.gather("side_got", row[:], "R s t -> S (R s) t")
src/gmlpl/layer.py:18:    yield
src/gmlpl/layer.py:20:    b.open_banks(3)
src/gmlpl/layer.py:24:    yield
src/gmlpl/layer.py:28:    yield
src/gmlpl/leave.py:8:    b.open_banks()
src/gmlpl/spatial.py:10:    b.open_banks()
src/gmlpl/spatial.py:11:    with Section(env, "side", [b.xT, every, side, st, wside, bside, "ident", "ones", "eye", "zeros"]) as s:
src/gmlpl/spatial.py:13:        banks = [b.bank(s) for q in range(2)]
src/gmlpl/spatial.py:23:            b.free[i] = s.mark("act", nc.scalar.activation(side[:, q, :], ps[:, 0:C.MINE], ACT.Gelu_apprx_tanh))
src/gmlpl/spatial.py:24:            s.need("dve", b.free[i])
src/gmlpl/spatial.py:26:        ps, i = b.bank(s)
src/gmlpl/spatial.py:29:        mm = nc.tensor.transpose(ps[0:12, 0:128], st[:].rearrange("p q s -> p (q s)"), k.ident_f[:])
src/gmlpl/spatial.py:31:        b.free[i] = s.mark("dve", nc.vector.tensor_copy(row[:], ps[0:12, 0:128]))
src/gmlpl/spatial.py:32:        s.ready(b.free[i], row)
src/gmlpl/spatial.py:37:    nc.tensor.transpose(ps[:].rearrange("p r q s -> p (r q s)"), got[:], k.ident_f[0:96, 0:96])
src/common/section.py:49:    def last(self, engine):
src/common/split.py:9:    def open_banks(self, n=4):
src/common/split.py:22:            ps, i = self.bank(s)
src/common/split.py:37:            ps, i = self.bank(s)
src/common/split.py:50:                ps, i = self.bank(s)
src/common/split.py:62:    b.open_banks()
src/common/split.py:65:    yield
src/common/split.py:66:    b.open_banks()
src/common/split.py:75:    b.open_banks()
src/common/split.py:80:    yield
src/common/packed.py:29:def row_picks(ident, src, rows, lo, width):
src/common/consts.py:7:    ("eye", 4 * EYE, "start", "end"), ("picks", 4 * (WIDTH - EYE), "start", "end"), ("eighth", 32, "start", "f5_qkv"), ("sum4_b", 32, "start", "f5_ffn"), ("ident", 256, "start", "end"), ("ones", 1024, "start", "end"),
src/common/consts.py:31:        self.eye, self.picks = env.fp("eye", [128, EYE]), env.fp("picks", [128, WIDTH - EYE])
src/common/consts.py:34:        self.ident_f, self.sum4 = self.eye[:, 0:128], self.eye[:, 128:132]
src/common/consts.py:35:        self.same_row = {1: self.ident_f, 2: cut["same2"], 4: cut["same4"]}
src/common/consts.py:48:        env.nc.scalar.copy(self.ident[:], self.ident_f)
src/common/ffn.py:16:    def open_banks(self, up=True, down=True):
src/common/ffn.py:69:        self.open_banks()
src/common/ffn.py:77:        self.open_banks(down=False)
src/common/ffn.py:80:        yield
src/common/ffn.py:81:        self.open_banks(up=False)
(63 lines in all)
~~~

The last grep closed two points: eye, which backs ident_f, lives to the end (src/common/consts.py lines 7 and 34), and the bank after five wraps to one whose free token spatial.py line 23 sets. The yields of src/fnetb/ffn.py were cut off, and section.py and arena headroom stayed unread. Does the changed kernel pass with these three left open?

## Verdict

1. The change splits got, mix, q and late y per set, spreads packed rows inside one tile, and moves the late modulation behind the scatters.
2. mod_c2: finish reads it after f5_out is entered. cd and sd start in f5_out (src/fnetb/config.py 11-12); the new end f5_out keeps mod_c2 apart from them under arena.py line 20. ident_f lives to the end.
3. Banks: mod_c2_ps in bank 3 is read by finish before late step 4; steps 1 to 3 use banks 0 to 2. Rest holds banks 4 and 0 (modulation.py 54), so column v in bank 3 does not touch it.
4. Exchange: one semaphore per buffer (exchange.py 6), and gather_rows slices rows itself (19).
5. begin reads slots 2 and 3, thus every[1]; products waits for every[0] (mixing.py 12, 20, 24).
6. Split: two side banks plus three turn banks make five; the next bank waits on the token of spatial.py 23.
7. f5 steps: late gains two yields and two pulls, early one and one (the late meanwhile).
8. Open: not all of fnetb's own yields were printed; the sub 1 path gains one yield, and hot and cold each gain one pull. Section's internals and the SBUF headroom for the rows tiles of 1536 bytes were not read; a failure there is unlikely.
9. The heaviest risk, mod_c2 against the f5_out weights, is closed.

Forecast: passes.

## The check

~~~text
tile_stack_f5_fnetb_gmlpl.py: 34 modules, 1741 lines
Relative error of output 0 in the simulator: 2.405e-03
Relative error of output 1 in the simulator: 4.561e-03
Relative error of output 2 in the simulator: 6.136e-03
1 passed
~~~

## What the pass rests on

The check passed, which settles the fnetb yields and the arena headroom for this kernel without showing how; section.py is taken up below. The five banks of side_columns are one choice of the change. What do the side matmuls wait for before they accumulate?

~~~text
$ cat -n src/gmlpl/spatial.py | sed -n '1,40p'
1	from src.common import norms, packed
2	from src.common.section import Section
3	from src.common.warm import fill, warm
4	from src.common.env import ACT, ALU, F32
5	from src.gmlpl import config as C
6	def side_columns(env, b, every, wside, bside):
7	    nc, k = env.nc, env.consts
8	    side, st = env.sb("side", [128, 2, C.MINE]), env.fp("side_st", [128, 2, 6])
9	    row = env.fp("side_row", [12, 128])
10	    b.open_banks(5)
11	    with Section(env, "side", [b.xT, every, side, st, wside, bside, "ident", "ones", "eye", "zeros"]) as s:
12	        banks = [b.bank(s) for q in range(2)]
13	        for ps, i in banks:
14	            for part in range(2):
15	                packed.full(nc, ps[:, 0:C.MINE], k.ones[0:1, 0:128], bside[:, part, :], part == 0, False)
16	        tokens, taken = b.turn(s, every), []
17	        for q, (ps, i) in enumerate(banks):
18	            for j in range(6):
19	                if j % 2 == 0:
20	                    s.need("pe", tokens[j // 2])
21	                mm = packed.full(nc, ps[:, 0:C.MINE], b.xT[:, j, q, :], wside[:, j, :], False, j == 5)
22	            s.need("act", s.mark("pe", mm))
23	            b.free[i] = s.mark("act", nc.scalar.activation(side[:, q, :], ps[:, 0:C.MINE], ACT.Gelu_apprx_tanh))
24	            s.need("dve", b.free[i])
25	            taken.append(s.mark("dve", nc.vector.bn_stats(st[:, q, :], side[:, q, :])))
26	        ps, i = b.bank(s)
27	        fill(env, 4, ps)
28	        s.need("pe", *taken)
29	        mm = nc.tensor.transpose(ps[0:12, 0:128], st[:].rearrange("p q s -> p (q s)"), k.ident_f[:])
30	        s.need("dve", s.mark("pe", mm))
31	        b.free[i] = s.mark("dve", nc.vector.tensor_copy(row[:], ps[0:12, 0:128]))
32	        s.ready(b.free[i], row)
33	    return side, row
34	def run(env, side, got, wposT, bpos, g_s, b_s):
35	    nc, k = env.nc, env.consts
36	    ps = env.ps("side_back", 6, (128, 8, 2, 6))
37	    nc.tensor.transpose(ps[:].rearrange("p r q s -> p (r q s)"), got[:], k.ident_f[0:96, 0:96])
38	    mixed = [env.ps(f"mixed_ps{c}", 3 + c) for c in range(3)]
39	    for c, out in enumerate(mixed):
40	        nc.tensor.matmul(out[:, 0:C.T].rearrange("p (q t) -> p q t", q=2), k.ones[0:1, 0:128], bpos, start=True, stop=False)
~~~

spatial.py names Section on its tiles. The Section class was left unread before the verdict. How does it order accesses inside the section, and what do need, mark and touch wait for in src/common/section.py?

~~~text
$ cat -n src/common/section.py | sed -n '1,60p'
1	from src.common.stream import Blocks, Row
2	SETS = 3
3	class Section:
4	    def __init__(self, env, name, tiles):
5	        self.env, self.nc, self.name, self.tiles = env, env.nc, name, []
6	        for tile in tiles:
7	            self.touch(tile)
8	        if not hasattr(env, "section_sems"):
9	            env.section_sems = [{e: env.tc.alloc_semaphore(f"sec{i}_{e}") for e in ("pe", "act", "dve")} for i in range(SETS)]
10	            env.sections = 0
11	        self.sems = env.section_sems[env.sections % SETS]
12	        env.sections += 1
13	        self.engines = {"pe": env.nc.tensor, "act": env.nc.scalar, "dve": env.nc.vector}
14	        self.marked = dict.fromkeys(self.sems, 0)
15	        self.seen = {e: dict.fromkeys(self.sems, 0) for e in self.sems}
16	        self.done = {}
17	    def __enter__(self):
18	        self.guard = self.env.tc.tile_critical(name=self.name, done=self.done)
19	        self.guard.__enter__()
20	        return self
21	    def __exit__(self, *error):
22	        for engine, n in self.marked.items():
23	            if n and not error[0]:
24	                self.done.setdefault((self.sems[engine], n), []).extend(t[:] for t in self.tiles)
25	        return self.guard.__exit__(*error)
26	    def touch(self, used):
27	        if isinstance(used, str):
28	            used = [getattr(self.env.consts, used)]
29	        elif isinstance(used, Row):
30	            used = [used.tile, self.env.consts.ones]
31	        elif isinstance(used, Blocks):
32	            used = used.tiles
33	        else:
34	            used = [used]
35	        self.tiles += [tile for tile in used if all(tile is not t for t in self.tiles)]
36	    def mark(self, engine, instruction):
37	        instruction.then_inc(self.sems[engine], 1)
38	        self.marked[engine] += 1
39	        return engine, self.marked[engine]
40	    def need(self, engine, *tokens):
41	        latest = {}
42	        for token in tokens:
43	            if token is not None:
44	                latest[token[0]] = max(latest.get(token[0], 0), token[1])
45	        for source, value in latest.items():
46	            if self.seen[engine][source] < value:
47	                self.engines[engine].wait_ge(self.sems[source], value)
48	                self.seen[engine][source] = value
49	    def last(self, engine):
50	        return engine, self.marked[engine]
51	    def ready(self, token, *tiles):
52	        tiles = [t for tile in tiles for t in (tile.tiles if isinstance(tile, Blocks) else [tile])]
53	        self.done.setdefault((self.sems[token[0]], token[1]), []).extend(t[:] for t in tiles)
~~~

Section orders its inside by need and mark tokens, with semaphores per engine; the side matmul with j 0 waits for tokens[0] and needs nothing of the third turn copy. Does side_columns fail when open_banks falls back to its four banks, so that the third turn lands in the bank that already holds the bias of q 0?

The fifth bank keeps the third turn of Split.turn out of the two banks that hold the opened bias sums of side_columns. With four banks the bank index wraps to 0, whose free token is not set. The transposes then overwrite the bias of q 0, and the matmul with j 0 writes the same bytes after waiting for tokens[0] alone, while the vector engine's copy of the third turn (tokens[2]) may still read them. The race detector should report PE against DVE on gm_ps0.

~~~diff
--- a/src/gmlpl/spatial.py
+++ b/src/gmlpl/spatial.py
@@ -7,7 +7,7 @@
     nc, k = env.nc, env.consts
     side, st = env.sb("side", [128, 2, C.MINE]), env.fp("side_st", [128, 2, 6])
     row = env.fp("side_row", [12, 128])
-    b.open_banks(5)
+    b.open_banks()
     with Section(env, "side", [b.xT, every, side, st, wside, bside, "ident", "ones", "eye", "zeros"]) as s:
         banks = [b.bank(s) for q in range(2)]
         for ps, i in banks:
~~~

Data race: the race detector likely stops the run on gm_ps0, with a tensor engine matmul write of side_columns (spatial.py line 21) unordered with the vector copy in Split.turn (split.py line 30).

~~~text
tile_stack_f5_fnetb_gmlpl.py: 34 modules, 1741 lines
E   concourse.bass_interp.WorkerFailure: Worker process crashed during simulation: 1 (exit code 1), 3 (exit code 1), 6 (exit code 1), 8 (exit code 1)
E   Worker 1 raised RuntimeError: I-2668: a transpose of 1- or 2-byte elements into gm_ps0_2642 clears the has_written bits of its PSUM bank on partitions 0-127 while an accumulation group is still open there (no stop=True yet): that group's next start=False matmul would overwrite its partial sums instead of accumulating
E   caused by RuntimeError: in instruction I-2668: OpDebugInfo(OpDebugInfoData { op_name: None, tensorizer_id: None, filename: Some("tile_stack_f5_fnetb_gmlpl.py"), lineno: Some(1332), bass_funcname: Some("common_split__Split.turn"), kernel_name: Some("test_tile_stack_f5_fnetb_gmlpl:timed_kernel"), 
E   (The other workers' errors are in this exception's `raised`, and on stderr.)
1 failed
~~~

## Why

The changed kernel passed, but the runs do not isolate what each part of the change contributes; one part was tried. In src/gmlpl/spatial.py, side_columns opens bias sums in gm_ps0 and gm_ps1 before b.turn, and open_banks(5) leaves three other banks for the three turns of src/common/split.py. With open_banks() and its four banks the third turn wraps to gm_ps0, and worker 1 raised at I-2668 in Split.turn: this transpose clears the has_written bits under the unfinished sum, whose next start=False matmul would then overwrite instead of add. The verdict was right; the try slipped in expecting a race between a later matmul and the copy, whereas the transpose itself was refused. In these runs side_columns failed when a turn transposed into a bank with an open bias sum, and held when none was open there.

Read before the verdict: src/f5/config.py:1-62, src/fnetb/config.py:1-41, src/common/arena.py:1-80, src/common/exchange.py:1-60, src/fnetb/mixing.py:1-50, src/schedule.py:1-80, src/common/split.py:1-70, src/f5/modulation.py:28-107.
